# Will this change to a Trainium2 kernel pass its check?

The kernel runs 3 model parts in a row (unet, mamba780, pythia1b) on the 8 cores of one Trainium2 chip. It is written with Tile and Bass and kept as a source tree under src/, which a build step joins into one file. The check builds it, runs it in the instruction-level simulator with the race detector on, and compares the outputs with a reference. The source before the change passes.

## The change

~~~diff
--- a/src/common/consts.py
+++ b/src/common/consts.py
@@ -12,5 +12,5 @@
     p, f = np.arange(128)[:, None], np.arange(32)[None, :]
     sixteen = p % 16 == f
     halves = [(p < 96) & (f[:, :24] == p % 12 + 12 * h) for h in range(2)]
-    return np.concatenate([sixteen, *halves, p % 32 == f], axis=1).astype(np.float32)
+    return np.concatenate([sixteen, *halves], axis=1).astype(np.float32)
 
--- a/src/mamba/config.py
+++ b/src/mamba/config.py
@@ -6,7 +6,7 @@
 CHUNKS = 10
 EXTRA = 4
 FOLD = ((0, 10, 128), (1, 11, 96), (8, 12, 16), (9, 13, 16))
-SHARE = STATE // 8
+U, BC, WIDTH = 0, 384, 640
 EPS = 1e-5
 MASK = -(2.0**100)
 EIGHT = ("core_a", "core_b", "hbm")
--- a/src/mamba/conv.py
+++ b/src/mamba/conv.py
@@ -1,9 +1,7 @@
-from src.common.exchange import to_all
 from src.common.kernel import ACT, ALU
-from src.mamba.config import SHARE
+TAPS = (3, 4, 0, 1, 2)
 LEFT = 8
-BANK = (1, 3, 4, 5)
-READY = (4, 5, 6, 7)
+READY = (5, 6, 4, 7, 8)
 def pad(k):
     k.dve.memset(k.sb["gT24"][:], 0.0)
     k.dve.memset(k.sb["uS"][:, :, 0:LEFT], 0.0).then_inc(k.sem("mc.dv"), 1)
@@ -11,41 +9,17 @@
     v = k.dve
     v.wait_ge(k.sem("mn.dv"), 2)
     v.wait_ge(k.sem("mj.pe"), READY[x])
-    v.tensor_tensor(k.sb["uS"][:, x, LEFT : LEFT + 384], k.ps[BANK[x]][:, 0:384], k.sb["Rb"][:], ALU.mult).then_inc(k.sem("mc.dv"), 1)
+    v.tensor_tensor(k.sb["uS"][:, x, LEFT : LEFT + 384], k.ps[1 + x][:, 0:384], k.sb["Rb"][:], ALU.mult).then_inc(k.sem("mc.dv"), 1)
 def taps(k, x):
     pe, s = k.pe, k.sb
-    pe.wait_ge(k.sem("mc.dv"), 4 + x)
+    pe.wait_ge(k.sem("mc.dv"), 2 + x)
     for j in range(4):
         at = LEFT - 3 + j
-        mm = pe.matmul(k.ps[BANK[x]][:, 0:384], s["dg"][:, 4 * (x - 1) + j], s["uS"][:, x, at : at + 384], start=(j == 0), stop=(j == 3))
+        mm = pe.matmul(k.ps[1 + x][:, 0:384], s["dg"][:, 4 * TAPS[x] + j], s["uS"][:, x, at : at + 384], start=(j == 0), stop=(j == 3))
     mm.then_inc(k.sem("mc.pe"), 1)
 def activate(k, x):
     a, s = k.act, k.sb
+    out = s["putT"][:] if x == 0 else s["getT"][:] if x == 1 else s["valT"][:, x - 2]
     a.wait_ge(k.sem("mc.pe"), 1 + x)
-    a.activation(s["valT"][:, x - 1], k.ps[BANK[x]][:, 0:384], ACT.Silu).then_inc(k.sem("mc.ac"), 1)
-def share(k, bank):
-    pe, s = k.pe, k.sb
-    pe.wait_ge(k.sem("mc.dv"), 2)
-    for j in range(4):
-        at = LEFT - 3 + j
-        mm = pe.matmul(bank[0:32, 0:384], s["dpg"][:, j], s["uS"][:, 0, at : at + 384], start=(j == 0), stop=(j == 3), tile_position=(0, 0))
-    mm.then_inc(k.sem("mc.pe"), 1)
-def share_send(k, bank):
-    s, a, v, ac, dv = k.sb, k.act, k.dve, k.sem("mc.ac"), k.sem("mc.dv")
-    x, e, m = bank[0:32, 0:384], s["pga"][:], s["pgm"][:]
-    a.wait_ge(k.sem("mc.pe"), 1)
-    a.activation(e, x, ACT.Abs).then_inc(ac, 1)
-    a.wait_ge(ac, 1)
-    a.activation(e, e, ACT.Exp, scale=-1.0).then_inc(ac, 1)
-    a.wait_ge(ac, 2)
-    a.activation(e, e, ACT.Ln, bias=1.0).then_inc(ac, 1)
-    v.wait_ge(ac, 3)
-    v.scalar_tensor_tensor(m, x, 0.0, e, ALU.min, ALU.subtract).then_inc(dv, 1)
-    a.wait_ge(dv, 3)
-    a.activation(m, m, ACT.Exp).then_inc(ac, 1)
-    v.wait_ge(ac, 4)
-    v.tensor_tensor(s["pgs"][:], x, m, ALU.mult).then_inc(dv, 1)
-    k.pool.wait_ge(dv, 4)
-    for b, name in enumerate(("putT", "getT")):
-        to_all(k, s[name][:], s["pgs"][b : 2 * SHARE : 2, :], "R c t -> S (R c) t", k.sem("mq.in"), k.sem("mg.l"))
+    a.activation(out, k.ps[1 + x][:, 0:384], ACT.Silu).then_inc(k.sem("mc.ac"), 1)
 
--- a/src/mamba/gate.py
+++ b/src/mamba/gate.py
@@ -3,7 +3,7 @@
 from src.mamba.config import MINE
 from src.mamba.ssd import CARRIED_DV, INSIDE
 def silu(k, c, bank):
-    k.act.wait_ge(k.sem("mj.pe"), 10 - c)
+    k.act.wait_ge(k.sem("mj.pe"), 11 - c)
     k.act.activation(k.sb["sz"][:, c], bank[:, 0:MINE], ACT.Silu, scale=k.sb["rst"][:, c : c + 1]).then_inc(k.sem("mg.ac"), 1)
 def gate(k, c, bank):
     s, v, a = k.sb, k.dve, k.act
--- a/src/mamba/plan.py
+++ b/src/mamba/plan.py
@@ -1,11 +1,11 @@
 from concourse import bass
 from src.common.arena import pack
 from src.common.kernel import BF, F32, P
-from src.mamba.config import CH, CHUNKS, EXTRA, HEADS, INNER, LAST, MINE, ROWS, SHARE, STATE
+from src.mamba.config import BC, CH, CHUNKS, EXTRA, HEADS, LAST, MINE, ROWS, U, WIDTH
 from src.unet.plan import LOADS as UNET_LOADS
 KC = CHUNKS + EXTRA
 PLAN = pack("CONST", 4096, [("tri", (P, 128), F32), ("ones_f", (P, 128), F32), ("mask4", (P, 512), BF), ("mask_f", (P, 512), F32)])
-PLAN += pack("MW", 0, [("wu", (P, KC, MINE), BF), ("wz", (P, KC, MINE), BF), ("wpg", (P, KC, 2 * SHARE), BF), ("wpi", (P, CHUNKS, 2 * SHARE), BF), ("wdt", (P, KC, HEADS), BF)])
+PLAN += pack("MW", 0, [("wub", (P, KC, WIDTH), BF), ("wz", (P, KC, MINE), BF), ("wdt", (P, KC, HEADS), BF)])
 PLAN += pack("CONST", 1632, [("tri_bf", (P, 128), BF), ("dah", (P, 18), BF), ("dal", (P, 18), BF), ("gT24", (P, 3, 32), BF)])
 PLAN += pack("MO", 0, [("wor", (P, 3, CH), BF)])
 PLAN += pack("UG", 0, [("rx", (ROWS, 3, CH), BF), ("r24", (96, 2, CH), BF), ("link", (P, 384), BF), ("put2", (P, 2, 128), BF), ("pb", (P, 2, CH), BF),
@@ -15,25 +15,24 @@
 PLAN += pack("UA", 6400, [
     ("E", (P, 18, 128), BF), ("vald", (P, 3, MINE), BF), ("vald2", (P, 2, MINE), BF), ("S1", (P, MINE), BF), ("S2", (P, MINE), BF),
     ("ysum", (P, 2, MINE), F32)])
-PLAN += pack("UA", 19456, [("wcol", (P, 10), BF), ("pick", (P, 112), BF)])
+PLAN += pack("UA", 19456, [("wcol", (P, 10), BF), ("pick", (P, 80), BF)])
 PLAN += pack("UA", 2560, [("xrow", (LAST, CH), BF), ("xres", (P, 12, LAST), BF)])
 PLAN += pack("MA", 0, [("sq", (P, CHUNKS, 384), BF)])
-PLAN += pack("MA", 0, [("pga", (32, 384), F32), ("pgm", (32, 384), F32)])
 PLAN += pack("MA", 0, [("sz", (P, 3, MINE), BF), ("mg", (P, 3, MINE), BF), ("gT", (P, 3, 384), BF), ("sqj", (P, MINE), BF)])
-PLAN += pack("MA", 7680, [("Rb", (P, 384), F32), ("uS", (P, 4, 392), BF), ("valT", (P, 3, 384), BF), ("putT", (P, 384), BF), ("getT", (P, 384), BF)])
+PLAN += pack("MA", 7680, [("Rb", (P, 384), F32), ("uS", (P, 5, 392), BF), ("valT", (P, 3, 384), BF), ("putT", (P, 384), BF), ("getT", (P, 384), BF)])
 PLAN += pack("MA", 16992, [
-    ("dg", (P, 12, 128), BF), ("dpg", (P, 4, 32), BF), ("dskip", (P, 3, 128), BF),
-    ("mvrow", (17, 128), BF), ("trow", (4, 512), BF), ("tpg", (4, 2 * SHARE), BF), ("brow3", (1, 18), BF), ("gcol", (P, 17), F32), ("tapc", (P, 16), F32), ("b18", (P, 18), F32), ("skc", (P, 3), F32), ("rst", (P, 3), F32),
+    ("dg", (P, 20, 128), BF), ("dskip", (P, 3, 128), BF), ("mvrow", (17, 128), BF), ("trow", (4, 640), BF), ("brow3", (1, 18), BF),
+    ("gcol", (P, 17), F32), ("tapc", (P, 20), F32), ("b18", (P, 18), F32), ("skc", (P, 3), F32), ("rst", (P, 3), F32),
     ("dx", (P, 18), F32), ("dl", (P, 18), F32), ("dt", (P, 18), F32), ("da", (P, 18), F32), ("na", (P, 6), F32), ("nrl", (P, 18), F32),
     ("tot", (P, 18), F32), ("er", (P, 18), F32), ("de", (P, 18), F32), ("et", (P, 18), F32), ("ssq", (P, 3), F32),
-    ("rs", (96, 3), F32), ("rs24", (24, 1), F32), ("pickx", (P, 112), F32),
+    ("rs", (96, 3), F32), ("rs24", (24, 1), F32), ("pickx", (P, 80), F32),
     ("f2", (P, 12), F32), ("f3", (P, 6), F32)])
 PLAN += pack("UG", 12288, [("pb2", (P, CH), BF)])
-PLAN += pack("MA", 16992, [("rxs", (96, 3, 512), BF)])
-PLAN += pack("MW", 23552, [("vald3", (P, MINE), BF), ("pgs", (32, 384), BF), ("p24", (96, 512), BF)])
+PLAN += pack("MA", 16992, [("rxs", (96, 3, 512), BF), ("vald3", (P, MINE), BF)])
+PLAN += pack("MA", 20992, [("p24", (96, 512), BF)])
 FIRST = UNET_LOADS
-L_U, L_UX, L_KP, L_Z, L_ZX, L_O = range(FIRST, FIRST + 6)
-LOADS = FIRST + 6
+L_U, L_UX, L_BC, L_BCX, L_KP, L_Z, L_ZX, L_O = range(FIRST, FIRST + 8)
+LOADS = FIRST + 8
 def _rows(dst, src):
     by = src.rearrange("(r q) n -> r q n", q=160)
     return [(dst[:, 0:8], src.rearrange("(r q) n -> q r n", q=160)[0:128])] + [(dst[:, 8 + h], by[:, 128 + h : 160 : 2]) for h in range(2)]
@@ -41,16 +40,12 @@
     last = src[1408:1440].rearrange("(c h) n -> c h n", h=2)
     return [(dst[:, 10], src[1280:1408]), (dst[0:96, 11], src[1440:1536]), (dst[0:16, 12:14], last)]
 def loads(k):
-    mine = k.ins["mamba780_w_u"][:, bass.ds(k.rank(k.sp) * MINE, MINE)]
-    return [[_rows(dst, src[0:1280]), _extra(dst, src)] for dst, src in ((k.sb["wu"], mine), (k.sb["wz"], k.ins["mamba780_w_z"]))]
-def shared(k, eng, x):
-    return [x[:, bass.ds(k.rank(eng) * SHARE + at, SHARE)] for at in (INNER, INNER + STATE)]
-def shared_loads(k):
+    wub, w = k.sb["wub"], {x: k.ins[f"mamba780_w_{x}"] for x in "zu"}
+    mine = w["u"][:, bass.ds(k.rank(k.sp) * MINE, MINE)]
     out = []
-    for b, src in enumerate(shared(k, k.pool, k.ins["mamba780_w_u"])):
-        dst = k.sb["wpg"][:, :, SHARE * b : SHARE * b + SHARE]
-        out += _rows(dst, src[0:1280]) + _extra(dst, src)
-    return out
+    for dst, src in ((wub[:, :, U:BC], mine), (wub[:, :, BC:WIDTH], w["u"][:, 3072:3328]), (k.sb["wz"], w["z"])):
+        out += [_rows(dst, src[0:1280]), _extra(dst, src)]
+    return out[:4], out[4:]
 def dt_loads(k):
     dst, src = k.sb["wdt"], k.ins["mamba780_w_dt"]
     return _rows(dst, src[0:1280]) + _extra(dst, src)
@@ -67,6 +62,6 @@
     out += [(r[12 + h : 13 + h, 0:16], g[1408 + h : 1440 : 2].unsqueeze(0), True) for h in range(2)]
     out += [(r[14:17, :], ins["g_o"].rearrange("(m p) -> m p", p=128), False)]
     mine = ins["taps"][:, bass.ds(k.rank(k.act) * MINE, MINE)]
-    out += [(s["trow"][:, 0:384], mine, False)] + [(s["tpg"][:, SHARE * b : SHARE * b + SHARE], x, False) for b, x in enumerate(shared(k, k.act, ins["taps"]))]
+    out += [(s["trow"][:, 0:384], mine, False), (s["trow"][:, 384:640], ins["taps"][:, 3072:3328], False)]
     return out + [(s["brow3"][:, 6 * i : 6 * i + 6], ins[x].unsqueeze(0), False) for i, x in enumerate(("dt_bias", "a_log", "skip"))]
 
--- a/src/mamba/prep.py
+++ b/src/mamba/prep.py
@@ -3,8 +3,8 @@
 from src.common.stream import loaded
 from src.common.turn import columns as turned, turn
 from src.mamba.config import FOLD, MASK
-from src.mamba.plan import L_U, L_UX, L_Z, L_ZX, vectors
-NVEC = 14
+from src.mamba.plan import L_BC, L_BCX, L_U, L_UX, L_Z, L_ZX, vectors
+NVEC = 13
 def columns_begin(k):
     k.dve.memset(k.sb["prow"][:], 0.0)
     k.dve.memset(k.sb["mvrow"][:], 0.0).then_inc(k.sem("mp.dv"), 1)
@@ -26,19 +26,15 @@
 def columns(k, bank):
     s, pe, v, tp, dv = k.sb, k.pe, k.dve, k.sem("mp.pe"), k.sem("mp.dv")
     b = bank[:].bitcast(BF)
-    v.wait_ge(k.sem("mp.ld"), 16 * (NVEC + 2))
-    four = s["tpg"][:].rearrange("j (b c) -> j c b", b=2).unsqueeze(1).to_broadcast([4, 4, 16, 2])
-    v.tensor_copy(s["trow"][:, 384:512].rearrange("j (g c b) -> j g c b", g=4, b=2), four).then_inc(k.sem("mp.t"), 1)
     pe.wait_ge(k.sem("mp.ld"), 16 * (NVEC + 2))
-    pe.wait_ge(k.sem("mp.t"), 1)
-    turn(k, [(b[:, 0:17], s["mvrow"][:]), *zip(turned(b[:, 32:48], 4, 4), turned(s["trow"][:], 4))])
+    turn(k, [(b[:, 0:17], s["mvrow"][:]), *zip(turned(b[:, 32:52], 5, 4), turned(s["trow"][:], 5))])
     pe.matmul(bank[:, 64:82], s["ones_bf"][0:1, :], s["brow3"][:]).then_inc(tp, 1)
     v.memset(s["wcol"][:], 1.0)
     v.wait_ge(tp, 1)
     v.wait_ge(k.sem("mp.pool"), 2)
     v.tensor_copy(s["mask4"][:], s["mask_f"][:]).then_inc(dv, 1)
     v.tensor_copy(s["gcol"][:], b[:, 0:17]).then_inc(dv, 1)
-    v.tensor_copy(s["tapc"][:], b[:, 32:48]).then_inc(dv, 1)
+    v.tensor_copy(s["tapc"][:], b[:, 32:52]).then_inc(dv, 1)
     v.tensor_copy(s["b18"][:], bank[:, 64:82]).then_inc(dv, 1)
     v.wait_ge(dv, 5)
     v.tensor_copy(s["skc"][0:64, :], s["b18"][0:64, 12:18:2])
@@ -52,9 +48,8 @@
 def diagonals(k):
     s, v = k.sb, k.dve
     v.wait_ge(k.sem("mp.dv"), 7)
-    for i in range(16):
-        out, ones = (s["dg"][:, i], s["eye_bf"][:]) if i < 12 else (s["dpg"][:, i - 12], s["pick"][:, 80:112])
-        v.tensor_scalar(out, ones, s["tapc"][:, i : i + 1], None, ALU.mult)
+    for i in range(20):
+        v.tensor_scalar(s["dg"][:, i], s["eye_bf"][:], s["tapc"][:, i : i + 1], None, ALU.mult)
     for m in range(3):
         mm = v.tensor_scalar(s["dskip"][:, m], s["eye_bf"][:], s["skc"][:, m : m + 1], None, ALU.mult)
     mm.then_inc(k.sem("mp.dv"), 1)
@@ -66,28 +61,25 @@
             eng.tensor_scalar(w[:, ch], w[:, ch], col, None, ALU.mult).then_inc(done, 1)
         else:
             eng.activation(w[:, ch], w[:, ch], ACT.Identity, scale=col).then_inc(done, 1)
-def repeated(k, w, src):
+def repeated(k, name):
+    w = k.sb[name]
     for ch, x, rows in FOLD:
-        k.dve.scalar_tensor_tensor(w[0:rows, ch], src[0:rows, x], k.sb["gcol"][0:rows, x : x + 1], w[0:rows, ch], ALU.mult, ALU.add).then_inc(k.sem("mp.w"), 1)
+        k.dve.scalar_tensor_tensor(w[0:rows, ch], w[0:rows, x], k.sb["gcol"][0:rows, x : x + 1], w[0:rows, ch], ALU.mult, ALU.add).then_inc(k.sem("mp.w"), 1)
 def gains(k):
-    for eng, loads in ((k.dve, (L_U, L_UX)), (k.act, (L_Z, L_ZX))):
+    for eng, loads in ((k.dve, (L_U, L_UX, L_BC, L_BCX)), (k.act, (L_Z, L_ZX))):
         for i in loads:
             eng.wait_ge(*loaded(k, i))
     k.act.wait_ge(k.sem("mp.dv"), 3)
-    scaled(k, k.dve, "wu", range(10))
+    scaled(k, k.dve, "wub", range(10))
     scaled(k, k.act, "wz", range(10))
     k.dve.wait_ge(k.sem("mp.w"), 10)
-    repeated(k, k.sb["wu"], k.sb["wu"])
+    repeated(k, "wub")
 def late_gains(k):
-    s, v, gain = k.sb, k.dve, k.sb["gcol"][:, 0:10].unsqueeze(2)
-    turned = s["wpg"][:].rearrange("p k (b c) -> p k c b", b=2)
-    pairs = s["wpi"][:].rearrange("p k (c b) -> p k c b", b=2)
-    gain4 = gain.unsqueeze(3).to_broadcast([128, 10, 16, 2])
-    v.wait_ge(k.sem("w.dt"), 16 * 18)
-    for at, w, src, g in ((15, s["wdt"], s["wdt"], gain.to_broadcast([128, 10, 6])), (20, pairs, turned, gain4)):
-        v.tensor_tensor(w[:, 0:10], src[:, 0:10], g, ALU.mult).then_inc(k.sem("mp.w"), 1)
-        v.wait_ge(k.sem("mp.w"), at)
-        repeated(k, w, src)
+    v, w = k.dve, k.sb["wdt"][:, 0:10]
+    v.wait_ge(k.sem("w.dt"), 16 * 6)
+    v.tensor_tensor(w, w, k.sb["gcol"][:, 0:10].unsqueeze(2).to_broadcast([128, 10, 6]), ALU.mult).then_inc(k.sem("mp.w"), 1)
+    v.wait_ge(k.sem("mp.w"), 15)
+    repeated(k, "wdt")
     v.wait_ge(k.sem("mp.wa"), 10)
-    repeated(k, k.sb["wz"], k.sb["wz"])
+    repeated(k, "wz")
 
--- a/src/mamba/proj.py
+++ b/src/mamba/proj.py
@@ -1,31 +1,26 @@
 from src.common.exchange import arrival
-from src.common.project import pieces, whole
-from src.mamba.config import CHUNKS, MINE
+from src.common.project import ALL, pieces, whole
+from src.mamba.config import BC, MINE, U
 from src.mamba.norm import GATHER
-def first(k, bank, aside):
-    y, w = k.sb["yT"], k.sb["wu"]
+def first(k, banks, aside):
+    y, w = k.sb["yT"], k.sb["wub"]
     k.pe.wait_ge(k.sem("mp.w"), 14)
     pieces(k, GATHER, 48, 256, 384, [
-        (bank, lambda ch, at=at: w[:, ch, at : at + 128], lambda ch, a, b: y[:, ch, a:b], k.sem("mj.pe")) for at in (0,)], (1, aside))
+        (bank, lambda ch, at=at: w[:, ch, at : at + 128], lambda ch, a, b: y[:, ch, a:b], k.sem("mj.pe")) for bank, at in zip(banks, (U, BC, BC + 128))], (2, aside))
 def dt(k, bank):
     y, w = k.sb["yT"], k.sb["wdt"]
     for piece, value in (("F", 96), ("B", 48)):
         k.pe.wait_ge(arrival(k, GATHER, piece), value)
-    k.pe.wait_ge(k.sem("mp.w"), 19)
+    k.pe.wait_ge(k.sem("mp.w"), 23)
     for i in range(3):
         whole(k, bank[:, 6 * i : 6 * i + 6], lambda ch: y[:, ch, 128 * i : 128 * i + 128], lambda ch: w[:, ch], k.sem("mj.pe"))
-def group(k, bank):
-    k.pe.wait_ge(k.sem("mp.w"), 24)
-    for ch in range(CHUNKS):
-        g = ch % 4
-        mm = k.pe.matmul(bank[32 * g : 32 * g + 32, 0:384], k.sb["wpi"][:, ch], k.sb["yT"][:, ch],
-                         start=(ch < 4), stop=(ch > 5), tile_position=(0, 32 * g))
-    mm.then_inc(k.sem("mj.pe"), 1)
 def channels(k, bank, at):
-    whole(k, bank[:, 0:384], lambda ch: k.sb["wu"][:, ch, at : at + 128], lambda ch: k.sb["yT"][:, ch], k.sem("mj.pe"))
-def gate(k, bank, i, sem, value):
+    whole(k, bank[:, 0:384], lambda ch: k.sb["wub"][:, ch, U + at : U + at + 128], lambda ch: k.sb["yT"][:, ch], k.sem("mj.pe"))
+def gate(k, bank, i, sem, value, chunks=ALL):
     y, w = k.sb["yT"], k.sb["wz"]
     k.pe.wait_ge(k.sem(sem), value)
-    k.pe.wait_ge(k.sem("mp.w"), 28)
-    whole(k, bank[:, 0:MINE], lambda ch: y[:, ch, 128 * i : 128 * i + 128], lambda ch: w[:, ch], k.sem("mj.pe"))
+    for ch in chunks:
+        mm = k.pe.matmul(bank[:, 0:MINE], y[:, ch, 128 * i : 128 * i + 128], w[:, ch], start=(ch == 0), stop=(ch == 9))
+    if 9 in chunks:
+        mm.then_inc(k.sem("mj.pe"), 1)
 
--- a/src/mamba/rows.py
+++ b/src/mamba/rows.py
@@ -19,7 +19,7 @@
 def squares_begin(k):
     k.pool.memset(k.sb["ssr"][:], 1.0)
 def spread_begin(k):
-    k.pool.wait_ge(k.sem("mc.pe"), 4)
+    k.pool.wait_ge(k.sem("mc.pe"), 5)
     k.pool.memset(k.sb["rxs"][:], 0.0).then_inc(k.sem("mr.rz"), 1)
 def squares_send(k):
     k.pool.wait_ge(k.sem("mg.sq"), 3)
--- a/src/mamba/ssd.py
+++ b/src/mamba/ssd.py
@@ -1,15 +1,15 @@
 from src.common.kernel import ALU, BF
 from src.mamba.config import HEAD, HEADS, MINE
-INSIDE, CARRIED_PE, CARRIED_DV = {2: 5, 1: 9, 0: 10}, {2: 6, 1: 8}, {2: 6, 1: 9}
-FIRST_DV = {2: 4, 1: 11, 0: 13}
-STATE_DV, STATE_PE, COPIED_DV = {2: 3, 1: 7}, {2: 4, 1: 7}, {2: 5, 1: 8}
+INSIDE, CARRIED_PE, CARRIED_DV = {2: 5, 1: 9, 0: 10}, {2: 6, 1: 8}, {2: 8, 1: 11}
+FIRST_DV = {2: 6, 1: 12, 0: 13}
+STATE_DV, STATE_PE, COPIED_DV = {2: 5, 1: 9}, {2: 4, 1: 7}, {2: 7, 1: 10}
 def heads(ap):
     return ap.rearrange("p (h e) -> p h e", h=HEADS)
 def over(col, c, n):
     return col[:, HEADS * c : HEADS * c + HEADS].unsqueeze(2).to_broadcast([128, HEADS, n])
 def link(k, bank):
     s, pe, a, v = k.sb, k.pe, k.act, k.dve
-    pe.wait_ge(k.sem("mq.in"), 32)
+    pe.wait_ge(k.sem("mc.ac"), 2)
     for c in range(3):
         t = slice(128 * c, 128 * c + 128)
         mm = pe.matmul(bank[:, t], s["putT"][:, t], s["getT"][:, t])
@@ -18,15 +18,13 @@
     a.copy(s["link"][:], bank[:, 0:384]).then_inc(k.sem("ms.ac"), 1)
     v.wait_ge(k.sem("ms.ac"), 1)
     v.wait_ge(k.sem("mf.ac"), 18)
-    linked(k, 2)
-def linked(k, c):
-    e = k.sb["E"][:, 6 * c : 6 * c + 6]
-    k.dve.tensor_tensor(e, e, k.sb["link"][:, 128 * c : 128 * c + 128].unsqueeze(1).to_broadcast([128, HEADS, 128]), ALU.mult).then_inc(k.sem("ms.dv"), 1)
+    for c in (2, 1, 0):
+        e = s["E"][:, 6 * c : 6 * c + 6]
+        v.tensor_tensor(e, e, s["link"][:, 128 * c : 128 * c + 128].unsqueeze(1).to_broadcast([128, HEADS, 128]), ALU.mult).then_inc(k.sem("ms.dv"), 1)
 def turn(k):
     s, pe, sp = k.sb, k.pe, k.sem("ms.pe")
     b4, b5, eye = k.ps[4][:].bitcast(BF), k.ps[5][:].bitcast(BF), s["eye_bf"]
-    pe.wait_ge(k.sem("mc.ac"), 7)
-    pe.wait_ge(k.sem("mq.in"), 32)
+    pe.wait_ge(k.sem("mc.ac"), 5)
     for c in range(3):
         for m in range(3):
             dst = (b4[:, 512 * c : 512 * c + 384] if c < 2 else b5[:, 0:384])[:, 128 * m : 128 * m + 128]
@@ -51,7 +49,6 @@
 def values1(k):
     k.dve.tensor_tensor(heads(k.sb["vald2"][:, 0]), turned(k, 0), over(k.sb["f2"], 0, HEAD), ALU.mult).then_inc(k.sem("ms.dv"), 1)
 def late_values(k, c):
-    linked(k, c)
     k.dve.tensor_tensor(heads(k.sb["vald"][:, c]), turned(k, c), over(k.sb["dt"], c, HEAD), ALU.mult).then_inc(k.sem("ms.dv"), 1)
 def state(k, n, bank):
     s, pe = k.sb, k.pe
--- a/src/schedule.py
+++ b/src/schedule.py
@@ -42,10 +42,9 @@
     conv.block3(k)
     after_gather(k, 2, k.sp)
     first, later = mamba.loads(k)
-    stream.issue(k, mamba.L_U, first + pythia.early(k) + later + mamba.output_loads(k))
+    stream.issue(k, mamba.L_U, first + pythia.early(k) + later)
     after_gather(k, 2, k.pool)
     stream.issue_by(k.pool, k.sem("w.dt"), mamba.dt_loads(k))
-    stream.issue_by(k.pool, k.sem("w.dt"), mamba.shared_loads(k))
     prep.columns(k, k.ps[7])
     prep.diagonals(k)
     warm(k, 24, k.ps[5])
@@ -61,9 +60,9 @@
     p_prep.keys(k, range(3, 6), (k.ps[0], k.ps[1]), k.ps[7])
 def mamba_stream(k, y0):
     after_gather(k, 4, k.sp)
-    stream.issue(k, pythia.L_VP, pythia.values(k) + pythia.key_value(k))
+    stream.issue(k, mamba.L_O, mamba.output_loads(k) + pythia.values(k) + pythia.key_value(k))
     output.own_rows(k, y0)
-    stream.issue(k, pythia.L_UP0, pythia.up(k, 0) + pythia.up(k, 1))
+    stream.issue(k, pythia.L_UP0, pythia.up(k, 0))
     rows.spread(k)
 def mamba_layer(k, y0):
     b = k.ps
@@ -72,41 +71,43 @@
     output.turn_rows(k, b[5])
     def aside(k):
         proj.dt(k, b[0])
-        proj.group(k, b[1])
         norm.sums(k, b[7])
-    proj.first(k, b[3], aside)
+    proj.first(k, (b[3], b[1], b[2]), aside)
     decay.steps(k, b[0])
     norm.spread(k, b[6])
-    m_conv.pad(k)
-    m_conv.scale(k, 0)
-    proj.channels(k, b[4], 128)
     decay.cumulate(k, b[0])
-    m_conv.share(k, b[2])
-    m_conv.share_send(k, b[2])
     decay.fades(k, 0, b[7], "mn.dv", 1)
     decay.fades(k, 1, b[0], "md.dv", 8)
     decay.fades(k, 2, b[6], "mn.dv", 2)
-    for x in (1, 2):
+    m_conv.pad(k)
+    for x in (0, 1, 2):
         m_conv.scale(k, x)
     decay.fades(k, 3, b[7], "mf.ac", 4)
     decay.fades(k, 4, b[0], "mf.ac", 8)
     decay.factors(k)
     load_table(k, SILU)
+    proj.channels(k, b[4], 128)
+    for x in (0, 1):
+        m_conv.taps(k, x)
+        m_conv.activate(k, x)
+    m_conv.scale(k, 3)
     k.pe.wait_ge(k.sem("un.y"), 4)
     proj.channels(k, b[5], 256)
-    m_conv.scale(k, 3)
+    m_conv.scale(k, 4)
+    k.pool.wait_ge(k.sem("mj.pe"), 6)
     rows.residual(k)
     output.send_rows(k, y0)
+    k.pe.wait_ge(k.sem("mf.ac"), 16)
+    ssd.link(k, b[7])
+    for x in (2, 3, 4):
+        m_conv.taps(k, x)
+        m_conv.activate(k, x)
     rows.spread_begin(k)
     rows.repeat(k)
-    for x in (1, 2, 3):
-        m_conv.taps(k, x)
-        m_conv.activate(k, x)
-    proj.gate(k, b[6], 2, "mf.ac", 12)
-    k.pe.wait_ge(k.sem("mf.ac"), 16)
-    ssd.link(k, b[7])
+    proj.gate(k, b[6], 2, "mf.ac", 12, range(0, 3))
+    ssd.turn(k)
+    proj.gate(k, b[6], 2, "mf.ac", 12, range(3, 10))
     gate.silu(k, 2, b[6])
-    ssd.turn(k)
     ssd.values(k)
     ssd.state(k, 2, b[0])
     ssd.state_copy(k, 2, b[0])
@@ -124,7 +125,7 @@
     ssd.carried_pe(k, 1, b[0])
     ssd.carried_dve(k, 1, b[0])
     ssd.late_values(k, 1)
-    proj.gate(k, b[3], 1, "ms.dv", 8)
+    proj.gate(k, b[3], 1, "ms.dv", 10)
     gate.silu(k, 1, b[3])
     ssd.inside(k, 1, b[5])
     ssd.late_values(k, 0)
@@ -135,7 +136,7 @@
     ssd.inside(k, 0, b[4])
     gate.turn(k, 1, b[3])
     gate.gate(k, 0, b[4])
-    rows.partial_pe(k, 0, b[0], (k.sem("ms.dv"), 9))
+    rows.partial_pe(k, 0, b[0], (k.sem("ms.dv"), 11))
     rows.copy(k, 0, b[0])
     gate.turn(k, 0, b[6])
     load_table(k, SQRT)
@@ -143,10 +144,9 @@
     p_prep.gains(k)
 def pythia_layer(k, y1):
     b = k.ps
-    k.sp.wait_ge(k.sem("mj.pe"), 10)
+    k.sp.wait_ge(k.sem("mj.pe"), 11)
     k.sp.wait_ge(k.sem("mg.r24"), 64)
-    k.sp.wait_ge(*sent(k, 6))
-    stream.issue(k, pythia.L_PO, pythia.out(k) + pythia.down(k, 0) + pythia.down(k, 1))
+    stream.issue(k, pythia.L_UP1, pythia.up(k, 1) + pythia.out(k) + pythia.down(k, 0) + pythia.down(k, 1))
     k.pe.wait_ge(k.sem("mg.t"), 4)
     m_output.sum24(k, b[6])
     rows.partial_pe(k, 1, b[7], (k.sem("mo.p24"), 1))
@@ -165,6 +165,8 @@
     rows.partial_pe(k, 5, b[3], (k.sem("mg.t"), 3))
     rows.copy(k, 5, b[3])
     rows.partial_send(k, 1)
+    rows.partial_pe(k, 6, b[7], rows.copied(k, 1))
+    rows.copy(k, 6, b[7])
     p_norm.affine(k, 0, "ha")
     p_norm.affine(k, 1, "hm")
     p_output.begin(k)
@@ -183,28 +185,26 @@
     ffn.up(k, b[0], range(4, 8))
     load_table(k, GELU)
     ffn.gelu(k, b[0])
-    for j, bank in ((0, b[2]), (1, b[7])):
-        rows.finish(k, j, bank, rows.copied(k, 5))
-        rows.send(k, y1[j], j)
+    for x, bank, y in ((7, b[2], 2), (8, b[5], 3)):
+        rows.partial_pe(k, x, bank, rows.copied(k, y))
+        rows.copy(k, x, bank)
+    rows.partial_send(k, 2)
     p_output.partial(k, b[1])
     p_output.send(k, b[1])
 def last_rows(k, y1):
     b = k.ps
-    for x, bank in ((6, b[0]), (7, b[3]), (8, b[4])):
-        rows.partial_pe(k, x, bank, (k.sem("pf.dv"), 1))
-        rows.copy(k, x, bank)
-    rows.partial_send(k, 2)
+    for j, bank in ((0, b[0]), (1, b[4]), (2, b[3])):
+        rows.finish(k, j, bank, (k.sem("pf.dv"), 1))
+        rows.send(k, y1[j], j)
     p_output.reduce_dve(k)
     rows.stored(k, 0)
     rows.stored(k, 1)
     p_output.rows(k, b[6])
-    rows.finish(k, 2, b[5])
-    rows.send(k, y1[2], 2)
     rows.stored(k, 2)
     k.pool.wait_ge(k.sem("po.y"), 16)
     for n in (3, 6):
         k.pool.wait_ge(*sent(k, n))
-    k.pool.wait_ge(k.sem("mg.l"), 16 * 8)
+    k.pool.wait_ge(k.sem("mg.l"), 16 * 6)
     k.pool.wait_ge(k.sem("mr.l"), 16 * 3)
     sends_done(k, 4)
 def store(k, out, dram):
~~~

## Review

The diff moves tiles in the MA and MW regions and renumbers many semaphore counts. In what order does src/schedule.py put the steps before the change, up to the Mamba layer?

~~~text
$ cat -n src/schedule.py | sed -n '1,80p'
1	from concourse import mybir
2	from src.common import arena, stream
3	from src.common.exchange import GAIN, arrival, on_rank0_wait, sends_done, sent
4	from src.common.kernel import BF
5	from src.common.warm import warm
6	from src.common.tables import EXP, GELU, SILU, SQRT, load_table
7	from src.mamba import conv as m_conv, decay, gate, norm, output as m_output, plan as mamba, prep, proj, rows, ssd
8	from src.pythia import attention as p_attention, ffn, norm as p_norm, output as p_output, plan as pythia, prep as p_prep, qkv as p_qkv
9	from src.unet import attention, conv, load, output, plan as unet
10	from src.unet.config import TAPS
11	def after_sends(k, n, *engs):
12	    for eng in engs:
13	        eng.wait_ge(*sent(k, n))
14	def after_gather(k, n, *engs):
15	    for eng in engs:
16	        eng.wait_ge(arrival(k, n, "B"), 16 * (n // 2 + 1))
17	def unet_layer(k):
18	    load.dmas(k)
19	    stream.issue(k, unet.L_C1, unet.taps(k, 1, TAPS[:2]))
20	    q, key = unet.query_key(k, "q"), unet.query_key(k, "k")
21	    load.turn(k)
22	    prep.columns_begin(k)
23	    rows.squares_begin(k)
24	    prep.masks(k)
25	    conv.block1(k)
26	    load.late_dmas(k)
27	    after_gather(k, 0, k.act)
28	    prep.dmas(k)
29	    warm(k, 27, k.ps[7])
30	    conv.convolve1(k)
31	    after_gather(k, 0, k.sp)
32	    stream.issue(k, unet.L_C2, unet.taps(k, 2, TAPS) + q[:1])
33	    conv.block2(k)
34	    after_sends(k, 1, k.sp, k.act)
35	    stream.issue(k, unet.L_K, key[:1] + q[1:] + key[1:])
36	    stream.issue_by(k.act, k.sem("w.v"), unet.value(k))
37	    stream.issue_by(k.act, k.sem("w.o"), unet.out(k))
38	    warm(k, 25, k.ps[0])
39	    conv.convolve2(k)
40	    after_sends(k, 1, k.pool)
41	    stream.issue_by(k.pool, k.sem("w.q"), pythia.query(k))
42	    conv.block3(k)
43	    after_gather(k, 2, k.sp)
44	    first, later = mamba.loads(k)
45	    stream.issue(k, mamba.L_U, first + pythia.early(k) + later + mamba.output_loads(k))
46	    after_gather(k, 2, k.pool)
47	    stream.issue_by(k.pool, k.sem("w.dt"), mamba.dt_loads(k))
48	    stream.issue_by(k.pool, k.sem("w.dt"), mamba.shared_loads(k))
49	    prep.columns(k, k.ps[7])
50	    prep.diagonals(k)
51	    warm(k, 24, k.ps[5])
52	    attention.run(k, p_prep.dmas)
53	    conv.send(k, 3, "gB")
54	    k.pe.wait_ge(k.sem("un.h"), 8)
55	    p_prep.keys(k, range(0, 3), (k.ps[4], k.ps[5]), k.ps[7])
56	    prep.gains(k)
57	    warm(k, 3, k.ps[7])
58	    output.project(k)
59	    prep.late_gains(k)
60	    p_prep.columns(k, k.ps[6])
61	    p_prep.keys(k, range(3, 6), (k.ps[0], k.ps[1]), k.ps[7])
62	def mamba_stream(k, y0):
63	    after_gather(k, 4, k.sp)
64	    stream.issue(k, pythia.L_VP, pythia.values(k) + pythia.key_value(k))
65	    output.own_rows(k, y0)
66	    stream.issue(k, pythia.L_UP0, pythia.up(k, 0) + pythia.up(k, 1))
67	    rows.spread(k)
68	def mamba_layer(k, y0):
69	    b = k.ps
70	    k.pe.wait_ge(k.sem("pk.ac"), 6)
71	    norm.squares(k)
72	    output.turn_rows(k, b[5])
73	    def aside(k):
74	        proj.dt(k, b[0])
75	        proj.group(k, b[1])
76	        norm.sums(k, b[7])
77	    proj.first(k, b[3], aside)
78	    decay.steps(k, b[0])
79	    norm.spread(k, b[6])
80	    m_conv.pad(k)
~~~

What follows in src/schedule.py from line 80 on, in the Mamba and Pythia layers?

~~~text
$ cat -n src/schedule.py | sed -n '80,159p'
80	    m_conv.pad(k)
81	    m_conv.scale(k, 0)
82	    proj.channels(k, b[4], 128)
83	    decay.cumulate(k, b[0])
84	    m_conv.share(k, b[2])
85	    m_conv.share_send(k, b[2])
86	    decay.fades(k, 0, b[7], "mn.dv", 1)
87	    decay.fades(k, 1, b[0], "md.dv", 8)
88	    decay.fades(k, 2, b[6], "mn.dv", 2)
89	    for x in (1, 2):
90	        m_conv.scale(k, x)
91	    decay.fades(k, 3, b[7], "mf.ac", 4)
92	    decay.fades(k, 4, b[0], "mf.ac", 8)
93	    decay.factors(k)
94	    load_table(k, SILU)
95	    k.pe.wait_ge(k.sem("un.y"), 4)
96	    proj.channels(k, b[5], 256)
97	    m_conv.scale(k, 3)
98	    rows.residual(k)
99	    output.send_rows(k, y0)
100	    rows.spread_begin(k)
101	    rows.repeat(k)
102	    for x in (1, 2, 3):
103	        m_conv.taps(k, x)
104	        m_conv.activate(k, x)
105	    proj.gate(k, b[6], 2, "mf.ac", 12)
106	    k.pe.wait_ge(k.sem("mf.ac"), 16)
107	    ssd.link(k, b[7])
108	    gate.silu(k, 2, b[6])
109	    ssd.turn(k)
110	    ssd.values(k)
111	    ssd.state(k, 2, b[0])
112	    ssd.state_copy(k, 2, b[0])
113	    ssd.inside(k, 2, b[1])
114	    ssd.carried_pe(k, 2, b[2])
115	    ssd.carried_dve(k, 2, b[2])
116	    gate.gate(k, 2, b[1])
117	    ssd.values1(k)
118	    gate.turn(k, 2, b[6])
119	    m_output.partial24(k, b[7])
120	    ssd.state(k, 1, b[3])
121	    ssd.state_copy(k, 1, b[3])
122	    k.pe.wait_ge(k.sem("mg.dv"), 1)
123	    m_output.residual_rows(k, b[1], b[2])
124	    ssd.carried_pe(k, 1, b[0])
125	    ssd.carried_dve(k, 1, b[0])
126	    ssd.late_values(k, 1)
127	    proj.gate(k, b[3], 1, "ms.dv", 8)
128	    gate.silu(k, 1, b[3])
129	    ssd.inside(k, 1, b[5])
130	    ssd.late_values(k, 0)
131	    gate.gate(k, 1, b[5])
132	    m_output.residual_turn(k, b[2])
133	    proj.gate(k, b[6], 0, "mg.t", 2)
134	    gate.silu(k, 0, b[6])
135	    ssd.inside(k, 0, b[4])
136	    gate.turn(k, 1, b[3])
137	    gate.gate(k, 0, b[4])
138	    rows.partial_pe(k, 0, b[0], (k.sem("ms.dv"), 9))
139	    rows.copy(k, 0, b[0])
140	    gate.turn(k, 0, b[6])
141	    load_table(k, SQRT)
142	    rows.squares_send(k)
143	    p_prep.gains(k)
144	def pythia_layer(k, y1):
145	    b = k.ps
146	    k.sp.wait_ge(k.sem("mj.pe"), 10)
147	    k.sp.wait_ge(k.sem("mg.r24"), 64)
148	    k.sp.wait_ge(*sent(k, 6))
149	    stream.issue(k, pythia.L_PO, pythia.out(k) + pythia.down(k, 0) + pythia.down(k, 1))
150	    k.pe.wait_ge(k.sem("mg.t"), 4)
151	    m_output.sum24(k, b[6])
152	    rows.partial_pe(k, 1, b[7], (k.sem("mo.p24"), 1))
153	    rows.copy(k, 1, b[7])
154	    rows.partial_pe(k, 2, b[2], (k.sem("mo.x"), 4))
155	    rows.copy(k, 2, b[2])
156	    rows.partial_send(k, 0)
157	    p_norm.mean(k, b[6][:, 312:336])
158	    rows.partial_pe(k, 3, b[5], (k.sem("mg.dv"), 2))
159	    rows.copy(k, 3, b[5])
~~~

The lines gave the order of the Mamba layer and the start of the Pythia layer; in the change ssd.link moves before the last three sets of taps, the channels call for 128 moves after the SILU table load, and a Pool wait is put before rows.residual. Which byte offsets and row types does src/mamba/plan.py give to the MW, MA, MO and UA tiles before the change?

~~~text
$ cat -n src/mamba/plan.py | sed -n '1,71p'
1	from concourse import bass
2	from src.common.arena import pack
3	from src.common.kernel import BF, F32, P
4	from src.mamba.config import CH, CHUNKS, EXTRA, HEADS, INNER, LAST, MINE, ROWS, SHARE, STATE
5	from src.unet.plan import LOADS as UNET_LOADS
6	KC = CHUNKS + EXTRA
7	PLAN = pack("CONST", 4096, [("tri", (P, 128), F32), ("ones_f", (P, 128), F32), ("mask4", (P, 512), BF), ("mask_f", (P, 512), F32)])
8	PLAN += pack("MW", 0, [("wu", (P, KC, MINE), BF), ("wz", (P, KC, MINE), BF), ("wpg", (P, KC, 2 * SHARE), BF), ("wpi", (P, CHUNKS, 2 * SHARE), BF), ("wdt", (P, KC, HEADS), BF)])
9	PLAN += pack("CONST", 1632, [("tri_bf", (P, 128), BF), ("dah", (P, 18), BF), ("dal", (P, 18), BF), ("gT24", (P, 3, 32), BF)])
10	PLAN += pack("MO", 0, [("wor", (P, 3, CH), BF)])
11	PLAN += pack("UG", 0, [("rx", (ROWS, 3, CH), BF), ("r24", (96, 2, CH), BF), ("link", (P, 384), BF), ("put2", (P, 2, 128), BF), ("pb", (P, 2, CH), BF),
12	                       ("ssg24", (LAST, 8), F32), ("ssr", (96, 8, 3), F32)])
13	PLAN += pack("UG", 9216, [("yb", (P, 3, 512), BF)])
14	PLAN += pack("MA", 7680, [("rb", (P, 3, CH), BF)])
15	PLAN += pack("UA", 6400, [
16	    ("E", (P, 18, 128), BF), ("vald", (P, 3, MINE), BF), ("vald2", (P, 2, MINE), BF), ("S1", (P, MINE), BF), ("S2", (P, MINE), BF),
17	    ("ysum", (P, 2, MINE), F32)])
18	PLAN += pack("UA", 19456, [("wcol", (P, 10), BF), ("pick", (P, 112), BF)])
19	PLAN += pack("UA", 2560, [("xrow", (LAST, CH), BF), ("xres", (P, 12, LAST), BF)])
20	PLAN += pack("MA", 0, [("sq", (P, CHUNKS, 384), BF)])
21	PLAN += pack("MA", 0, [("pga", (32, 384), F32), ("pgm", (32, 384), F32)])
22	PLAN += pack("MA", 0, [("sz", (P, 3, MINE), BF), ("mg", (P, 3, MINE), BF), ("gT", (P, 3, 384), BF), ("sqj", (P, MINE), BF)])
23	PLAN += pack("MA", 7680, [("Rb", (P, 384), F32), ("uS", (P, 4, 392), BF), ("valT", (P, 3, 384), BF), ("putT", (P, 384), BF), ("getT", (P, 384), BF)])
24	PLAN += pack("MA", 16992, [
25	    ("dg", (P, 12, 128), BF), ("dpg", (P, 4, 32), BF), ("dskip", (P, 3, 128), BF),
26	    ("mvrow", (17, 128), BF), ("trow", (4, 512), BF), ("tpg", (4, 2 * SHARE), BF), ("brow3", (1, 18), BF), ("gcol", (P, 17), F32), ("tapc", (P, 16), F32), ("b18", (P, 18), F32), ("skc", (P, 3), F32), ("rst", (P, 3), F32),
27	    ("dx", (P, 18), F32), ("dl", (P, 18), F32), ("dt", (P, 18), F32), ("da", (P, 18), F32), ("na", (P, 6), F32), ("nrl", (P, 18), F32),
28	    ("tot", (P, 18), F32), ("er", (P, 18), F32), ("de", (P, 18), F32), ("et", (P, 18), F32), ("ssq", (P, 3), F32),
29	    ("rs", (96, 3), F32), ("rs24", (24, 1), F32), ("pickx", (P, 112), F32),
30	    ("f2", (P, 12), F32), ("f3", (P, 6), F32)])
31	PLAN += pack("UG", 12288, [("pb2", (P, CH), BF)])
32	PLAN += pack("MA", 16992, [("rxs", (96, 3, 512), BF)])
33	PLAN += pack("MW", 23552, [("vald3", (P, MINE), BF), ("pgs", (32, 384), BF), ("p24", (96, 512), BF)])
34	FIRST = UNET_LOADS
35	L_U, L_UX, L_KP, L_Z, L_ZX, L_O = range(FIRST, FIRST + 6)
36	LOADS = FIRST + 6
37	def _rows(dst, src):
38	    by = src.rearrange("(r q) n -> r q n", q=160)
39	    return [(dst[:, 0:8], src.rearrange("(r q) n -> q r n", q=160)[0:128])] + [(dst[:, 8 + h], by[:, 128 + h : 160 : 2]) for h in range(2)]
40	def _extra(dst, src):
41	    last = src[1408:1440].rearrange("(c h) n -> c h n", h=2)
42	    return [(dst[:, 10], src[1280:1408]), (dst[0:96, 11], src[1440:1536]), (dst[0:16, 12:14], last)]
43	def loads(k):
44	    mine = k.ins["mamba780_w_u"][:, bass.ds(k.rank(k.sp) * MINE, MINE)]
45	    return [[_rows(dst, src[0:1280]), _extra(dst, src)] for dst, src in ((k.sb["wu"], mine), (k.sb["wz"], k.ins["mamba780_w_z"]))]
46	def shared(k, eng, x):
47	    return [x[:, bass.ds(k.rank(eng) * SHARE + at, SHARE)] for at in (INNER, INNER + STATE)]
48	def shared_loads(k):
49	    out = []
50	    for b, src in enumerate(shared(k, k.pool, k.ins["mamba780_w_u"])):
51	        dst = k.sb["wpg"][:, :, SHARE * b : SHARE * b + SHARE]
52	        out += _rows(dst, src[0:1280]) + _extra(dst, src)
53	    return out
54	def dt_loads(k):
55	    dst, src = k.sb["wdt"], k.ins["mamba780_w_dt"]
56	    return _rows(dst, src[0:1280]) + _extra(dst, src)
57	def output_loads(k):
58	    by = k.ins["mamba780_w_o"].rearrange("(m p) n -> p m n", p=128)
59	    return [[(k.sb["wor"][:, m], by[:, m]) for m in range(3)]]
60	def vectors(k):
61	    s, ins = k.sb, {x: k.ins[f"mamba780_{x}"] for x in ("g_a", "taps", "dt_bias", "a_log", "skip", "g_o")}
62	    g, r = ins["g_a"], s["mvrow"]
63	    by = g[0:1280].rearrange("(r q) -> r q", q=160)
64	    out = [(r[0:8, :], by[:, 0:128], False)]
65	    out += [(r[8 + h : 9 + h, :].rearrange("o (r c) -> o r c", r=8), by[:, 128 + h : 160 : 2].unsqueeze(0), True) for h in range(2)]
66	    out += [(r[10:11, :], g[1280:1408].unsqueeze(0), False), (r[11:12, 0:96], g[1440:1536].unsqueeze(0), False)]
67	    out += [(r[12 + h : 13 + h, 0:16], g[1408 + h : 1440 : 2].unsqueeze(0), True) for h in range(2)]
68	    out += [(r[14:17, :], ins["g_o"].rearrange("(m p) -> m p", p=128), False)]
69	    mine = ins["taps"][:, bass.ds(k.rank(k.act) * MINE, MINE)]
70	    out += [(s["trow"][:, 0:384], mine, False)] + [(s["tpg"][:, SHARE * b : SHARE * b + SHARE], x, False) for b, x in enumerate(shared(k, k.act, ins["taps"]))]
71	    return out + [(s["brow3"][:, 6 * i : 6 * i + 6], ins[x].unsqueeze(0), False) for i, x in enumerate(("dt_bias", "a_log", "skip"))]
~~~

How does src/common/arena.py turn a region name and an offset into an address?

~~~text
$ cat -n src/common/arena.py | sed -n '1,37p'
1	from contextlib import contextmanager
2	from src.common.kernel import BF, F32, P
3	BASE, END = 16640, 229344
4	SIZES = dict(CONST=8192, UW=33280, UG=23040, UA=19968, MO=9216, PK=49152, MA=27648, MW=29696, YT=7680, SPARE=4832)
5	START, _at = {}, BASE
6	for _name, _size in SIZES.items():
7	    START[_name] = _at
8	    _at += _size
9	assert _at <= END and not any(x % 256 for x in START.values()), START
10	def pack(region, byte, tensors):
11	    rows = []
12	    for name, shape, dtype in tensors:
13	        size = 2 if dtype == BF else 4
14	        for n in shape[1:]:
15	            size *= n
16	        rows.append((name, shape, dtype, region, byte))
17	        byte += (size + 31) // 32 * 32
18	    assert byte <= SIZES[region], (region, name, byte)
19	    return rows
20	def place(k, plan):
21	    for name, shape, dtype, region, byte in plan:
22	        k.sb[name] = k.nc.alloc_sbuf_tensor_at(name, list(shape), dtype, offset=START[region] + byte)
23	def banks(k):
24	    for i in range(8):
25	        k.ps[i] = k.nc.alloc_psum_tensor(f"bank{i}", [P, 512], F32)
26	@contextmanager
27	def section(k, name, ready=(), engines=("pe", "act", "dve", "pool", "sp")):
28	    k.sb.touched, k.ps.touched, done = frozenset(), frozenset(), {}
29	    with k.tc.tile_critical(name=name, done=done):
30	        yield
31	        tiles = [t[:] for t in (*(k.sb[n] for n in sorted(k.sb.touched)), *(k.ps[i] for i in sorted(k.ps.touched)))]
32	        for e in engines:
33	            fin = k.sem(f"{name}.{e}")
34	            getattr(k, e).nop().then_inc(fin, 1)
35	            done[(fin, 1)] = tiles
36	        for sem, tensors in ready:
37	            done[(k.sem(sem), 1)] = [t[:] for t in tensors]
~~~

Which Unet tiles does src/unet/plan.py place, at which offsets, and how many loads does it number?

~~~text
$ cat -n src/unet/plan.py | sed -n '1,74p'
1	from concourse import bass
2	from src.common.kernel import BF, F32, P
3	from src.unet.config import CHUNKS, MINE, POS
4	PLAN = [
5	    ("eye", (P, 128), F32, "CONST", 0),
6	    ("groups", (P, 512), BF, "CONST", 512),
7	    ("groups_f", (P, 512), F32, "UA", 14944),
8	    ("eye_bf", (P, 128), BF, "CONST", 2560),
9	    ("ones_bf", (P, 128), BF, "CONST", 2816),
10	    ("wc1", (P, CHUNKS, 3, MINE), BF, "UW", 0),
11	    ("wc2", (P, CHUNKS, 3, MINE), BF, "UW", 9600),
12	    ("wq", (P, CHUNKS, 192), BF, "UW", 19200),
13	    ("wk", (P, CHUNKS, 192), BF, "UW", 23040),
14	    ("wv", (P, CHUNKS, MINE), BF, "UW", 26880),
15	    ("wo", (P, CHUNKS, MINE), BF, "UW", 30080),
16	    ("gA", (P, CHUNKS, POS), BF, "UG", 0),
17	    ("gB", (P, CHUNKS, POS), BF, "UG", 10240),
18	    ("xt", (P, 4, MINE), BF, "UA", 0),
19	    ("x0", (P, 512), BF, "UA", 1280),
20	    ("x1", (P, 128), BF, "UA", 2304),
21	    ("xn0", (P, 512), F32, "UA", 2560),
22	    ("xn1", (P, 128), F32, "UA", 4608),
23	    ("h0", (P, 512), BF, "UA", 5120),
24	    ("h1", (P, 128), BF, "UA", 6144),
25	    ("vrow", (16, MINE), BF, "UA", 6400),
26	    ("vrow4", (16, 128), BF, "UA", 6720),
27	    ("vec", (P, 11, 2), F32, "UA", 6976),
28	    ("gn_st", (P, 12), F32, "UA", 7072),
29	    ("gn_mv", (P, 4), F32, "UA", 7136),
30	    ("gn_gm", (P, 4), F32, "UA", 7168),
31	    ("gn_hi", (P, 4), BF, "CONST", 1536),
32	    ("gn_lo", (P, 4), BF, "CONST", 1568),
33	    ("gn_ms", (P, 2), F32, "CONST", 1600),
34	    ("gn_sc", (P, 2), F32, "UA", 7200),
35	    ("gn_bi", (P, 2), F32, "UA", 7232),
36	    ("brow", (4, 128), BF, "UA", 7264),
37	    ("brv", (1, MINE), BF, "UA", 7520),
38	    ("bcol", (P, 4), F32, "UA", 7840),
39	    ("bvb", (P, MINE), F32, "UA", 7872),
40	    ("q0", (P, 512), BF, "UA", 8512),
41	    ("k0", (P, 512), BF, "UA", 9536),
42	    ("qs", (P, 256), BF, "UA", 10560),
43	    ("ks", (P, 512), BF, "UA", 11072),
44	    ("v0", (P, 4, MINE), BF, "UA", 12096),
45	    ("negm", (P, 3, 4), BF, "UA", 13376),
46	    ("mrow", (P, 512), BF, "UA", 13408),
47	    ("mrowc", (P, 256), BF, "UA", 14432),
48	    ("rec0", (P, 512), F32, "UA", 14944),
49	    ("rec1", (P, 128), F32, "UA", 16992),
50	    ("inv64", (P, 128), BF, "CONST", 3072),
51	    ("warm", (P, 512), BF, "MA", 26496),
52	    ("neghalf", (P, 128), F32, "CONST", 3456),
53	    ("pt", (P, 2, 4, 512), BF, "UG", 0),
54	    ("ptc", (P, 4, 512), BF, "MA", 12288),
55	    ("yT", (P, CHUNKS, 384), BF, "YT", 0),
56	]
57	L_C1, L_C2, L_Q, L_K, L_QS, L_KS = 0, 2, 5, 6, 7, 8
58	LOADS = 9
59	def _rows(dst, src):
60	    by = src.rearrange("(r q) n -> r q n", q=160)
61	    return [(dst[:, 0:8], src.rearrange("(r q) n -> q r n", q=160)[0:128])] + [(dst[:, 8 + h], by[:, 128 + h : 160 : 2]) for h in range(2)]
62	def taps(k, c, js):
63	    return [_rows(k.sb[f"wc{c}"][:, :, j], k.ins[f"unet_w_c{c}"][j]) for j in js]
64	def query_key(k, x):
65	    dst, src, odd = k.sb[f"w{x}"], k.ins[f"unet_w_{x}"], k.rank(k.sp) % 2
66	    return [_rows(dst[:, :, 0:128], src[:, bass.ds(odd * 192, 128)]), _rows(dst[:, :, 128:192], src[:, 128:192])]
67	def value(k):
68	    dst, src, odd = k.sb["wv"], k.ins["unet_w_v"], k.rank(k.act) % 2
69	    return _rows(dst[:, :, 0:128], src[:, bass.ds(odd * 192, 128)]) + _rows(dst[:, :, 128:160], src[:, bass.ds(odd * 32 + 128, 32)])
70	def out(k):
71	    src, wo = k.ins["unet_w_o"], k.sb["wo"]
72	    by = src.rearrange("(k q) n -> q k n", q=320)
73	    last = src.rearrange("(k q) n -> k q n", q=320)[:, 128:192].rearrange("k (x h) n -> k x (h n)", h=2)
74	    return [(wo[:, 0:8:2], by[0:128]), (wo[:, 1:8:2], by[192:320]), (wo[:, 8:10].rearrange("p h n -> p (h n)"), last)]
~~~

Which Pythia tiles does src/pythia/plan.py place and how are its loads numbered?

~~~text
$ cat -n src/pythia/plan.py | sed -n '1,43p'
1	from src.common.arena import pack
2	from src.common.kernel import BF, F32, P
3	from src.mamba.plan import L_KP, LOADS as MAMBA_LOADS
4	from src.pythia.config import CHUNKS, HEAD, NROWS, OWN, TOK, UP
5	PLAN = pack("PK", 0, [("kT", (P, 2, TOK, 128), BF), ("pwq", (P, CHUNKS, HEAD), BF), ("pwk", (P, CHUNKS, HEAD), BF), ("pwv", (P, CHUNKS, HEAD), BF),
6	                      ("vp", (P, TOK, HEAD), BF)])
7	PLAN += pack("MA", 0, [("kp", (P, TOK, HEAD), BF)])
8	PLAN += pack("UW", 0, [("wup", (P, CHUNKS, 128 * UP), BF)])
9	PLAN += [("wdown", (P, UP, 2048), BF, "MW", 0), ("pwo", (P, 2, 2048), BF, "MW", 32768)]
10	PLAN += pack("SPARE", 3584, [("prow", (NROWS, 128), BF), ("pcol", (P, NROWS), F32), ("rot", (64, 64), BF)])
11	PLAN += pack("UA", 1280, [("y2row", (TOK, 2048), BF)])
12	PLAN += pack("UA", 6400, [
13	    ("xT", (P, CHUNKS, TOK), BF), ("ha", (P, CHUNKS, TOK), BF), ("hm", (P, CHUNKS, TOK), BF), ("pgain", (P, 4, CHUNKS, TOK), BF), ("pt1", (P, CHUNKS, TOK), BF),
14	    ("xf", (P, OWN, TOK), F32), ("xsq", (P, OWN, TOK), BF), ("xh", (P, OWN, TOK), BF), ("rsb", (P, TOK), F32), ("lnm", (P, TOK), F32), ("lnr", (P, TOK), F32),
15	    ("dgs", (TOK, TOK), F32), ("qk", (P, 2, 2, TOK), BF), ("vT", (P, 2, TOK), F32), ("prod", (P, 2, TOK), F32), ("sS", (P, TOK), F32),
16	    ("pe1", (TOK, 130), BF), ("pT", (P, TOK), BF), ("dg2", (TOK, 2, TOK), F32), ("rp", (P, 2, TOK), F32), ("mixT", (P, 2, TOK), BF),
17	    ("upb", (P, UP, TOK), F32), ("hid", (P, UP, TOK), BF), ("eye8", (P, 128), BF)])
18	PLAN += pack("MA", 0, [("rv", (P, 8, 2 * TOK), F32), ("po", (P, CHUNKS, TOK), F32), ("ysl", (P, 2, TOK), F32),
19	                          ("y2s", (TOK, HEAD), BF), ("smx", (TOK, 4), F32)])
20	L_VP, L_WK, L_WV, L_UP0, L_UP1, L_PO, L_DN0, L_DN1 = range(MAMBA_LOADS, MAMBA_LOADS + 8)
21	def _thirds(dst, src, cuts):
22	    return [(dst[:, a:b], src[:, a:b]) for a, b in zip(cuts, cuts[1:])]
23	def _columns(dst, src, cuts):
24	    return [(dst[:, :, a:b], src[:, :, a:b]) for a, b in zip(cuts, cuts[1:])]
25	def _rows(x):
26	    return x.rearrange("(k p) n -> p k n", p=128)
27	def early(k):
28	    past = k.ins["pythia1b_k_past"].rearrange("b o s e -> s (b o) e")
29	    return [_thirds(k.sb["kp"], past, (0, 8, 16, 24))]
30	def query(k):
31	    return [(k.sb["pwq"][:], _rows(k.ins["pythia1b_w_q"]))]
32	def key_value(k):
33	    return [_thirds(k.sb[f"pw{x}"], _rows(k.ins[f"pythia1b_w_{x}"]), (0, 6, 11, 16)) for x in "kv"]
34	def values(k):
35	    return [_thirds(k.sb["vp"], k.ins["pythia1b_v_past"].rearrange("b o s e -> s (b o) e"), (0, 8, 16, 24))]
36	def up(k, half):
37	    chunks = slice(8 * half, 8 * half + 8)
38	    return [_columns(k.sb["wup"][:, chunks], _rows(k.ins["pythia1b_w_up"])[:, chunks], (0, 512, 768, 1024))]
39	def down(k, half):
40	    chunks = slice(4 * half, 4 * half + 4)
41	    return [_columns(k.sb["wdown"][:, chunks], _rows(k.ins["pythia1b_w_down"])[:, chunks], (0, 768, 1408, 2048))]
42	def out(k):
43	    return [_columns(k.sb["pwo"], _rows(k.ins["pythia1b_w_o"]), (0, 768, 1408, 2048))]
~~~

Which waits does src/mamba/ssd.py hold at its unchanged lines, and how do they fit the renumbered counts?

~~~text
$ cat -n src/mamba/ssd.py | sed -n '1,80p'
1	from src.common.kernel import ALU, BF
2	from src.mamba.config import HEAD, HEADS, MINE
3	INSIDE, CARRIED_PE, CARRIED_DV = {2: 5, 1: 9, 0: 10}, {2: 6, 1: 8}, {2: 6, 1: 9}
4	FIRST_DV = {2: 4, 1: 11, 0: 13}
5	STATE_DV, STATE_PE, COPIED_DV = {2: 3, 1: 7}, {2: 4, 1: 7}, {2: 5, 1: 8}
6	def heads(ap):
7	    return ap.rearrange("p (h e) -> p h e", h=HEADS)
8	def over(col, c, n):
9	    return col[:, HEADS * c : HEADS * c + HEADS].unsqueeze(2).to_broadcast([128, HEADS, n])
10	def link(k, bank):
11	    s, pe, a, v = k.sb, k.pe, k.act, k.dve
12	    pe.wait_ge(k.sem("mq.in"), 32)
13	    for c in range(3):
14	        t = slice(128 * c, 128 * c + 128)
15	        mm = pe.matmul(bank[:, t], s["putT"][:, t], s["getT"][:, t])
16	    mm.then_inc(k.sem("ms.pe"), 1)
17	    a.wait_ge(k.sem("ms.pe"), 1)
18	    a.copy(s["link"][:], bank[:, 0:384]).then_inc(k.sem("ms.ac"), 1)
19	    v.wait_ge(k.sem("ms.ac"), 1)
20	    v.wait_ge(k.sem("mf.ac"), 18)
21	    linked(k, 2)
22	def linked(k, c):
23	    e = k.sb["E"][:, 6 * c : 6 * c + 6]
24	    k.dve.tensor_tensor(e, e, k.sb["link"][:, 128 * c : 128 * c + 128].unsqueeze(1).to_broadcast([128, HEADS, 128]), ALU.mult).then_inc(k.sem("ms.dv"), 1)
25	def turn(k):
26	    s, pe, sp = k.sb, k.pe, k.sem("ms.pe")
27	    b4, b5, eye = k.ps[4][:].bitcast(BF), k.ps[5][:].bitcast(BF), s["eye_bf"]
28	    pe.wait_ge(k.sem("mc.ac"), 7)
29	    pe.wait_ge(k.sem("mq.in"), 32)
30	    for c in range(3):
31	        for m in range(3):
32	            dst = (b4[:, 512 * c : 512 * c + 384] if c < 2 else b5[:, 0:384])[:, 128 * m : 128 * m + 128]
33	            mm = pe.transpose(dst, s["valT"][:, m, 128 * c : 128 * c + 128], eye[:])
34	        if c == 1:
35	            mm.then_inc(sp, 1)
36	    for c in range(2):
37	        mm = pe.transpose(b5[:, 512 + 128 * c : 640 + 128 * c], s["putT"][:, 128 * c : 128 * c + 128], eye[:])
38	    mm.then_inc(sp, 1)
39	def turned(k, c):
40	    b4, b5 = k.ps[4][:].bitcast(BF), k.ps[5][:].bitcast(BF)
41	    return heads(b4[:, 512 * c : 512 * c + 384] if c < 2 else b5[:, 0:384])
42	def values(k):
43	    s, v, a, sp, dv = k.sb, k.dve, k.act, k.sem("ms.pe"), k.sem("ms.dv")
44	    a.wait_ge(sp, 3)
45	    a.copy(s["put2"][:].rearrange("p c n -> p (c n)"), k.ps[5][:].bitcast(BF)[:, 512:768]).then_inc(k.sem("ms.ac"), 1)
46	    v.wait_ge(sp, 2)
47	    v.tensor_tensor(heads(s["vald3"][:]), turned(k, 0), over(s["f3"], 0, HEAD), ALU.mult).then_inc(dv, 1)
48	    v.tensor_tensor(heads(s["vald2"][:, 1]), turned(k, 1), over(s["f2"], 1, HEAD), ALU.mult).then_inc(dv, 1)
49	    v.wait_ge(k.sem("ms.ac"), 2)
50	    v.tensor_tensor(heads(s["vald"][:, 2]), turned(k, 2), over(s["dt"], 2, HEAD), ALU.mult).then_inc(dv, 1)
51	def values1(k):
52	    k.dve.tensor_tensor(heads(k.sb["vald2"][:, 0]), turned(k, 0), over(k.sb["f2"], 0, HEAD), ALU.mult).then_inc(k.sem("ms.dv"), 1)
53	def late_values(k, c):
54	    linked(k, c)
55	    k.dve.tensor_tensor(heads(k.sb["vald"][:, c]), turned(k, c), over(k.sb["dt"], c, HEAD), ALU.mult).then_inc(k.sem("ms.dv"), 1)
56	def state(k, n, bank):
57	    s, pe = k.sb, k.pe
58	    pe.wait_ge(k.sem("ms.dv"), STATE_DV[n])
59	    pe.wait_ge(k.sem("ms.ac"), 2)
60	    terms = ((0, s["vald3"][:]), (1, s["vald2"][:, 1])) if n == 2 else ((0, s["vald2"][:, 0]),)
61	    for c, val in terms:
62	        mm = pe.matmul(bank[:, 0:MINE], s["put2"][:, c], val, start=(c == 0), stop=(c == n - 1))
63	    mm.then_inc(k.sem("ms.pe"), 1)
64	def state_copy(k, n, bank):
65	    k.dve.wait_ge(k.sem("ms.pe"), STATE_PE[n])
66	    k.dve.tensor_copy(k.sb[f"S{n}"][:], bank[:, 0:MINE]).then_inc(k.sem("ms.dv"), 1)
67	def inside(k, c, bank):
68	    s, pe = k.sb, k.pe
69	    pe.wait_ge(k.sem("ms.dv"), FIRST_DV[c])
70	    for m in range(3):
71	        pe.matmul(bank[:, 128 * m : 128 * m + 128], s["valT"][:, m, 128 * c : 128 * c + 128], s["dskip"][:, m], start=(m == 0), stop=False, skip_group_check=True)
72	    for h in range(HEADS):
73	        mm = pe.matmul(bank[:, HEAD * h : HEAD * h + HEAD], s["E"][:, 6 * c + h], s["vald"][:, c, HEAD * h : HEAD * h + HEAD],
74	                       start=False, stop=(h == HEADS - 1), skip_group_check=True)
75	    mm.then_inc(k.sem("ms.pe"), 1)
76	def carried_pe(k, c, bank):
77	    k.pe.wait_ge(k.sem("ms.dv"), COPIED_DV[c])
78	    k.pe.matmul(bank[:, 0:MINE], k.sb["getT"][:, 128 * c : 128 * c + 128], k.sb[f"S{c}"][:]).then_inc(k.sem("ms.pe"), 1)
79	def carried_dve(k, c, bank):
80	    k.dve.wait_ge(k.sem("ms.pe"), CARRIED_PE[c])
~~~

How do the functions of src/common/project.py count their increments and place the aside?

~~~text
$ cat -n src/common/project.py | sed -n '1,31p'
1	from src.common.exchange import arrival
2	ALL = range(10)
3	def pieces(k, n, value, cut, width, products, aside=None):
4	    def part(product, chunks, a, b, first, last):
5	        bank, lhs, rhs, done = product
6	        for ch in chunks:
7	            mm = k.pe.matmul(bank[:, a:b], lhs(ch), rhs(ch, a, b), start=(first and ch == 0), stop=(last and ch == 7), skip_group_check=True)
8	        if last and done is not None:
9	            mm.then_inc(done, 1)
10	    k.pe.wait_ge(arrival(k, n, "A"), value)
11	    for i, p in enumerate(products):
12	        if aside and aside[0] == i:
13	            aside[1](k)
14	        part(p, range(8), 0, cut, True, False)
15	    if aside and aside[0] == len(products):
16	        aside[1](k)
17	    k.pe.wait_ge(arrival(k, n, "F"), 2 * value)
18	    for p in products:
19	        part(p, (8, 9), 0, width, False, False)
20	    k.pe.wait_ge(arrival(k, n, "B"), value)
21	    for p in products:
22	        part(p, range(8), cut, width, False, True)
23	def whole(k, bank, lhs, rhs, done):
24	    for ch in ALL:
25	        mm = k.pe.matmul(bank, lhs(ch), rhs(ch), start=(ch == 0), stop=(ch == 9))
26	    mm.then_inc(done, 1)
27	def folded(k, bank, lhs, rhs, done):
28	    for ch in ALL:
29	        for j in range(4):
30	            mm = k.pe.matmul(bank[32 * j : 32 * j + 32, 0:128], lhs(ch), rhs(ch, j), start=(ch == 0), stop=(ch == 9), tile_position=(0, 32 * j))
31	    mm.then_inc(done, 1)
~~~

The Pythia plan places wdown from MW byte 0 and pwo at MW 32768. With the change p24 leaves MW for MA 20992, inside the bytes of dg (MA 16992, 20 times 256 bytes). Hazards: p24, vald3 and rxs over live dg; the dropped wait on send 6; counts of mj.pe, ms.dv, mc.ac, mg.l; banks 2, 5, 7. Who writes p24?

~~~text
$ cat -n src/mamba/output.py | sed -n '1,67p'
1	from src.common.exchange import to_all
2	from src.common.kernel import ALU, AXIS, BF
3	from src.common.roots import by_act
4	from src.common.stream import loaded
5	from src.common.turn import columns, turn
6	from src.mamba.config import EPS, INNER, LAST
7	from src.mamba.plan import L_O
8	def residual_rows(k, bank_a, bank_b):
9	    s, a = k.sb, k.act
10	    wide, fold, x = bank_a[:].bitcast(BF), bank_b[:].bitcast(BF), s["xrow"]
11	    rows = columns(wide[0:LAST], 8) + columns(fold[0:LAST], 2)
12	    turn(k, [(dst, s["yT"][:, ch, 384 - LAST : 384]) for ch, dst in enumerate(rows)]).then_inc(k.sem("mo.xp"), 1)
13	    by = x[:, 0:1280].rearrange("p (r q) -> p r q", q=160)
14	    a.wait_ge(k.sem("mo.xp"), 1)
15	    a.copy(by[:, :, 0:128], wide[0:LAST, 0:1024].rearrange("p (r q) -> p r q", q=128))
16	    for h in range(2):
17	        a.copy(by[:, :, 128 + h : 160 : 2], fold[0:LAST, 128 * h : 128 * h + 128].rearrange("p (r c) -> p r c", r=8)).then_inc(k.sem("mo.x"), 1)
18	    a.wait_ge(k.sem("mo.x"), 2)
19	    a.copy(x[:, 1280:1536], x[:, 0:256]).then_inc(k.sem("mo.x"), 1)
20	def residual_turn(k, bank):
21	    s, pe, a, x = k.sb, k.pe, k.act, k.sb["xrow"]
22	    turned = bank[:].bitcast(BF)[:, 0 : 12 * LAST]
23	    pe.wait_ge(k.sem("mo.x"), 3)
24	    turn(k, zip(columns(turned, 12, LAST), columns(x[:], 12))).then_inc(k.sem("mo.xp"), 1)
25	    a.wait_ge(k.sem("mo.xp"), 2)
26	    a.copy(s["xres"][:].rearrange("p c t -> p (c t)"), turned).then_inc(k.sem("mo.x"), 1)
27	def partial24(k, bank):
28	    s, pe, a, p = k.sb, k.pe, k.act, k.pool
29	    pe.wait_ge(*loaded(k, L_O))
30	    pe.wait_ge(k.sem("mg.t"), 1)
31	    for m in range(3):
32	        for n in range(3):
33	            mm = pe.matmul(bank[32 * n : 32 * n + 32, :], s["gT24"][:, m], s["wor"][:, m, 512 * n : 512 * n + 512], start=(m == 0), stop=(m == 2),
34	                           tile_position=(0, 32 * n))
35	    mm.then_inc(k.sem("mo.pe24"), 1)
36	    a.wait_ge(k.sem("mo.pe24"), 1)
37	    a.copy(s["p24"][:], bank[0:96, :]).then_inc(k.sem("mo.p24"), 1)
38	    here, sent = k.sem("mg.r24"), k.sem("agl0")
39	    p.wait_ge(k.sem("mg.sq"), 1)
40	    to_all(k, s["ssg24"][:].unsqueeze(2), s["ssq"][128 - LAST : 128, 2:3], "R p i -> S p R i", here, sent)
41	    p.wait_ge(k.sem("mo.p24"), 1)
42	    for n in range(3):
43	        to_all(k, s["r24"][:, :, 512 * n : 512 * n + 512], s["p24"][32 * n : 32 * n + LAST, :], "R (h a) c -> S (R a) h c", here, sent, h=2)
44	def sum24(k, bank):
45	    s, pe, v, dv = k.sb, k.pe, k.dve, k.sem("mo.dv24")
46	    bank_s = bank[:, 12 * LAST : 13 * LAST]
47	    pe.wait_ge(k.sem("mg.r24"), 64)
48	    for ch in range(12):
49	        for h in range(2):
50	            mm = pe.matmul(bank[:, LAST * ch : LAST * ch + LAST], s["r24"][:, h, 128 * ch : 128 * ch + 128], s["pick"][0:96, 32 + 24 * h : 56 + 24 * h],
51	                           start=(h == 0), stop=(h == 1))
52	    mm.then_inc(k.sem("mo.pe24"), 1)
53	    v.wait_ge(k.sem("mg.r24"), 64)
54	    v.tensor_reduce(s["rs24"][:], s["ssg24"][:], AXIS.X, ALU.add).then_inc(dv, 1)
55	    v.wait_ge(dv, 1)
56	    v.tensor_scalar(s["dgs"][:], s["eye"][0:LAST, 0:LAST], s["rs24"][:], None, ALU.mult).then_inc(dv, 1)
57	    pe.wait_ge(dv, 2)
58	    pe.matmul(bank_s, s["ones_f"][0:LAST, :], s["dgs"][:]).then_inc(k.sem("mo.pe24"), 1)
59	    v.wait_ge(k.sem("mo.pe24"), 3)
60	    v.tensor_scalar(s["rsb"][:], bank_s, 1.0 / INNER, EPS, ALU.mult, ALU.add).then_inc(dv, 1)
61	    by_act(k, s["rsb"][:], dv, 3, k.sem("mo.rs"), 1)
62	    v.wait_ge(dv, 4)
63	    y = bank[:, 0 : 12 * LAST].rearrange("p (c t) -> p c t", t=LAST)
64	    v.tensor_tensor(s["xf"][:], y, s["rsb"][:].unsqueeze(1).to_broadcast([128, 12, LAST]), ALU.mult).then_inc(dv, 1)
65	    v.wait_ge(dv, 5)
66	    v.wait_ge(k.sem("mo.x"), 4)
67	    v.tensor_tensor(s["xT"][:, 0:12], s["xf"][:], s["xres"][:], ALU.add).then_inc(dv, 1)
~~~

The plans give the offsets, and the change reorders the row blocks 6, 7, 8 and the finish steps. Which waits, counts and tiles do the row functions of src/mamba/rows.py use?

~~~text
$ cat -n src/mamba/rows.py | sed -n '1,78p'
1	from src.common.exchange import GAIN, deal, on_rank0_wait, to_rank0
2	from src.common.kernel import ALU, AXIS
3	from src.common.roots import by_pool
4	from src.mamba.config import CH, EPS, INNER, ROWS
5	BLOCKS = (2, 1, 0)
6	WHO = "daaaaaada"
7	def residual(k):
8	    s, p = k.sb, k.pool
9	    p.wait_ge(k.sem("un.y"), 4)
10	    deal(k, s["rx"][:, :, 0:1280], s["xt"][:, 0:3], "R (S a) i c -> S a i (R c)", k.sem("mr.x"), k.sem("mg.l"))
11	def repeat(k):
12	    k.pool.wait_ge(k.sem("mr.x"), 16)
13	    k.pool.tensor_copy(k.sb["rx"][:, :, 1280:CH], k.sb["rx"][:, :, 0:256]).then_inc(k.sem("mr.dup"), 1)
14	def spread(k):
15	    k.sp.wait_ge(k.sem("mr.dup"), 1)
16	    k.sp.wait_ge(k.sem("mr.rz"), 1)
17	    for n in range(3):
18	        k.sp.dma_start(out=k.sb["rxs"][32 * n : 32 * n + ROWS], in_=k.sb["rx"][:, :, 512 * n : 512 * n + 512]).then_inc(k.sem("mr.rx"), 16)
19	def squares_begin(k):
20	    k.pool.memset(k.sb["ssr"][:], 1.0)
21	def spread_begin(k):
22	    k.pool.wait_ge(k.sem("mc.pe"), 4)
23	    k.pool.memset(k.sb["rxs"][:], 0.0).then_inc(k.sem("mr.rz"), 1)
24	def squares_send(k):
25	    k.pool.wait_ge(k.sem("mg.sq"), 3)
26	    for n in range(3):
27	        deal(k, k.sb["ssr"][32 * n : 32 * n + ROWS], k.sb["ssq"][:], "R (S a) i -> S a R i", k.sem("mr.s"), k.sem("mg.l"))
28	def squares_scale(k):
29	    v, dv, rs = k.dve, k.sem("mr.dv"), k.sb["rs"][:]
30	    v.wait_ge(k.sem("mr.s"), 48)
31	    v.tensor_reduce(rs, k.sb["ssr"][:].rearrange("p r i -> p i r"), AXIS.X, ALU.add).then_inc(dv, 1)
32	    v.wait_ge(dv, 1)
33	    v.tensor_scalar(rs, rs, 1.0 / INNER, EPS, ALU.mult, ALU.add).then_inc(dv, 1)
34	    k.pool.wait_ge(dv, 2)
35	    by_pool(k, rs).then_inc(k.sem("mr.pool"), 1)
36	def copied(k, x):
37	    return k.sem(f"mr.e{WHO[x]}"), WHO[: x + 1].count(WHO[x])
38	def partial_pe(k, x, bank, *waits):
39	    s, pe, i, n = k.sb, k.pe, BLOCKS[x // 3], x % 3
40	    for wait in ((k.sem("mg.t"), 2 + x // 3), *waits):
41	        pe.wait_ge(*wait)
42	    for m in range(3):
43	        mm = pe.matmul(bank[:], s["gT"][:, m, 128 * i : 128 * i + 128], s["wor"][:, m, 512 * n : 512 * n + 512], start=(m == 0), stop=(m == 2))
44	    mm.then_inc(k.sem("mr.pe"), 1)
45	def copy(k, x, bank):
46	    j, n = x // 3, x % 3
47	    eng = {"a": k.act, "d": k.dve}[WHO[x]]
48	    dst = (k.sb["pb"][:, j] if j < 2 else k.sb["pb2"][:])[:, 512 * n : 512 * n + 512]
49	    eng.wait_ge(k.sem("mr.pe"), x + 1)
50	    (eng.copy if WHO[x] == "a" else eng.tensor_copy)(dst, bank[:]).then_inc(copied(k, x)[0], 1)
51	def partial_send(k, j):
52	    k.pool.wait_ge(k.sem("mr.s"), 48)
53	    for x in range(3 * j, 3 * j + 3):
54	        k.pool.wait_ge(*copied(k, x))
55	    src = k.sb["pb"][:, j] if j < 2 else k.sb["pb2"][:]
56	    deal(k, k.sb["rb"][:, BLOCKS[j]], src, "R (S a) c -> S (R a) c", k.sem(f"mr.r{j}"), k.sem("mr.l"))
57	def finish(k, j, bank, *waits):
58	    s, pe, v, i = k.sb, k.pe, k.dve, BLOCKS[j]
59	    for wait in ((k.sem(f"mr.r{j}"), 16), *waits):
60	        pe.wait_ge(*wait)
61	    for n in range(3):
62	        mm = pe.matmul(bank[32 * n : 32 * n + 32, :], s["pick"][:, 0:32], s["rb"][:, i, 512 * n : 512 * n + 512], tile_position=(0, 32 * n))
63	    mm.then_inc(k.sem("mr.fin"), 1)
64	    for wait in ((k.sem("mr.fin"), j + 1), (k.sem("mr.pool"), 1), (k.sem("mr.rx"), 48)):
65	        v.wait_ge(*wait)
66	    v.scalar_tensor_tensor(s["yb"][0:96, i], bank[0:96, :], s["rs"][:, i : i + 1], s["rxs"][:, i], ALU.mult, ALU.add).then_inc(k.sem("mr.y"), 1)
67	def send(k, dram, j):
68	    out = dram.rearrange("(s a) c -> s a c", s=8)
69	    def moves(r):
70	        return [(out[r, :, 512 * n : 512 * n + 512], k.sb["yb"][32 * n : 32 * n + ROWS, BLOCKS[j]]) for n in range(3)]
71	    k.pool.wait_ge(k.sem("mr.y"), j + 1)
72	    k.act.wait_ge(k.sem("mr.y"), j + 1)
73	    for dst, src in moves(0):
74	        k.act.dma_start(out=dst, in_=src).then_inc(k.sem(f"mo.own{j}"), 16)
75	    to_rank0(k, moves, f"mo.rows{j}")
76	def stored(k, j):
77	    k.pool.wait_ge(k.sem(f"mo.own{j}"), 48)
78	    on_rank0_wait(k, f"mo.rows{j}", GAIN, f"y1.{j}")
~~~

The lines close dg: vald3 (20064 to 20832) and p24 (20992 to 22016) follow the mc.ac 5 wait of ssd.turn, and rxs waits for mc.pe 5. Does unet/output.py read banks 1 and 2 before Mamba overwrites them, and when does gather 4 leave?

~~~text
$ cat -n src/unet/output.py | sed -n '1,31p'
1	from src.common.exchange import gather160, to_rank0
2	from src.common.kernel import ALU, BF
3	from src.common.project import folded, pieces
4	from src.common.turn import columns, turn
5	from src.unet.config import BO, CUT, MINE
6	def project(k):
7	    v, s, o, y, g, w, vec = k.dve, k.sb, k.sem("un.o"), k.sem("un.y"), k.sb["gB"], k.sb["wo"], k.sb["vec"]
8	    k.pe.wait_ge(k.sem("w.o"), 16 * 3)
9	    pieces(k, 3, 32, CUT, 512, [(k.ps[2], lambda ch: w[:, ch, 0:128], lambda ch, a, b: g[:, ch, a:b], o)])
10	    folded(k, k.ps[3], lambda ch: w[:, ch, 128:160], lambda ch, j: g[:, ch, 128 * j : 128 * j + 128], o)
11	    v.wait_ge(o, 1)
12	    v.scalar_tensor_tensor(s["x0"][:], k.ps[2][:], vec[:, BO, 0:1], s["xn0"][:], ALU.add, ALU.add).then_inc(y, 1)
13	    v.wait_ge(o, 2)
14	    v.scalar_tensor_tensor(s["x1"][:], k.ps[3][:, 0:128], vec[:, BO, 1:2], s["xn1"][:], ALU.add, ALU.add).then_inc(y, 1)
15	    gather160(k, 4, s["yT"], s["x0"][:, 0:384], s["x1"], CUT, y, 2)
16	def turn_rows(k, bank):
17	    pe, v, s, o, y = k.pe, k.dve, k.sb, k.sem("un.o"), k.sem("un.y")
18	    bank = bank[:].bitcast(BF)
19	    pe.wait_ge(y, 2)
20	    turn(k, zip(columns(bank, 5), [*columns(s["x0"][:], 4), s["x1"][:]])).then_inc(o, 1)
21	    v.wait_ge(o, 3)
22	    v.tensor_copy(s["xt"][:, :, 0:128], bank[:, 0:512].rearrange("p (i c) -> p i c", i=4)).then_inc(y, 1)
23	    v.tensor_copy(s["xt"][:, :, 128:160], bank[:, 512:640].rearrange("p (j c) -> p j c", j=4)).then_inc(y, 1)
24	def rows_view(dram):
25	    return dram.rearrange("(i p) c -> p i c", p=128)
26	def own_rows(k, dram):
27	    k.sp.wait_ge(k.sem("un.y"), 4)
28	    k.sp.dma_start(out=rows_view(dram)[:, :, 0:MINE], in_=k.sb["xt"][:]).then_inc(k.sem("un.own"), 16)
29	def send_rows(k, dram):
30	    k.pool.wait_ge(k.sem("un.y"), 4)
31	    to_rank0(k, lambda r: [(rows_view(dram)[:, :, MINE * r : MINE * r + MINE], k.sb["xt"][:])], "un.rows")
~~~

Which lines of the pythia folder wait for Mamba semaphores, name a load, or increment mg.l, agl0 or pf.dv?

~~~text
$ grep -rnE '"(m[a-z]\.[a-z0-9]+|agl0|agl1|w\.dt|pf\.[a-z]+|un\.[a-z]+)"|loaded\(|L_|pick|to_all|deal|gather160|k\.ps\[' src/pythia
src/pythia/norm.py:12:    pe.wait_ge(k.sem("mo.dv24"), 6)
src/pythia/norm.py:14:    k.act.wait_ge(k.sem("mo.dv24"), 6)
src/pythia/output.py:1:from src.common.exchange import deal, to_all
src/pythia/output.py:6:from src.pythia.plan import L_DN0, L_DN1, L_PO
src/pythia/output.py:16:    pe.wait_ge(ring(k, L_PO), TURN * (L_PO // RING + 1))
src/pythia/output.py:21:    for load in (L_DN0, L_DN1):
src/pythia/output.py:23:    pe.wait_ge(k.sem("pf.ac"), 1)
src/pythia/output.py:34:    deal(k, s["rv"][:], s["po"][:].rearrange("p c t -> p (c t)"), "R p (S f) -> S p R f", k.sem("po.r"), k.sem("mg.l"))
src/pythia/output.py:49:    to_all(k, s["y2row"][:], s["y2s"][:], "R p c -> S p (R c)", k.sem("po.y"), k.sem("mg.l"))
src/pythia/plan.py:3:from src.mamba.plan import L_KP, LOADS as MAMBA_LOADS
src/pythia/plan.py:20:L_VP, L_WK, L_WV, L_UP0, L_UP1, L_PO, L_DN0, L_DN1 = range(MAMBA_LOADS, MAMBA_LOADS + 8)
src/pythia/attention.py:4:from src.pythia.plan import L_VP
src/pythia/attention.py:50:    pe.wait_ge(ring(k, L_VP), TURN * (L_VP // RING + 1))
src/pythia/ffn.py:4:from src.pythia.plan import L_UP0, L_UP1
src/pythia/ffn.py:8:    for load in (L_UP0, L_UP1):
src/pythia/ffn.py:14:        mm.then_inc(k.sem("pf.pe"), 1)
src/pythia/ffn.py:17:    v.wait_ge(k.sem("pf.pe"), 1)
src/pythia/ffn.py:19:    v.tensor_tensor(s["upb"][:], bank[:, 0 : TOK * UP].rearrange("p (j t) -> p j t", t=TOK), bias, ALU.add).then_inc(k.sem("pf.dv"), 1)
src/pythia/ffn.py:20:    a.wait_ge(k.sem("pf.dv"), 1)
src/pythia/ffn.py:21:    a.activation(s["hid"][:], s["upb"][:], ACT.Gelu_apprx_tanh).then_inc(k.sem("pf.ac"), 1)
src/pythia/qkv.py:4:from src.pythia.plan import L_WK, L_WV
src/pythia/qkv.py:10:    pe.wait_ge(*((k.sem("w.q"), 16) if i == 0 else loaded(k, (L_WK, L_WV)[i - 1])))
src/pythia/prep.py:5:from src.pythia.plan import L_KP
src/pythia/prep.py:32:    pe.wait_ge(ring(k, L_KP), TURN * (L_KP // RING + 1))
~~~

The residual, the three squares and two Pythia sends leave mg.l with six in all. How does the run of the changed kernel come out? Simulator group tracking for the split gate in bank 6 was not read.

## Verdict

1. The change computes all 256 B and C channels on each core and drops the exchange over mq.in.
2. Memory: wub, wz and wdt end at 17920+10752+192=28864 of 29696. uS through getT end at 16992. vald3 (20064) and p24 (20992 to 22016) reuse dg. ssd.turn waits for mc.ac 5, hence mc.pe 5, before both writes; dskip starts at 22112. rxs waits for mc.pe 5.
3. SP loses the wait on send 6. wdown no longer covers p24, and mj.pe 11 follows the reads of weights and yT.
4. Weightiest risk: the remote rx write hits other cores' pt at UG 0. Pool formerly waited for mc.dv 4; now mj.pe 6 follows the full gather 4 arrival in pieces, which other cores send after attention.
5. Counts: mj.pe is dt 3, first 4 to 6, channels 7 and 8, gates 9 to 11. ms.dv is links 3, values 6, copy 7, carried 8, values1 9, copy 10, carried 11, late 12 and 13. NVEC is 8+2+3. w.dt is 96, mp.w is 23, mg.l is 1+3+2.
6. Banks: bank 2 follows gather 4; link in bank 7 follows mf.ac 16; row blocks 6 to 8 wait for the copies of banks 7, 2 and 5; finish waits for pf.dv 1.
7. Queues: L_O and L_UP1 keep index order, and no cycle was found. The open group in bank 6 stays unread in the libraries; likely harmless. The kernel likely passes.

Forecast: passes.

## The check

~~~text
tile_stack_unet_mamba780_pythia1b.py: 39 modules, 1902 lines
Relative error of output 0 in the simulator: 2.766e-03
Relative error of output 1 in the simulator: 4.553e-03
Relative error of output 2 in the simulator: 5.439e-03
1 passed
~~~

## What the pass rests on

The run passed, with relative errors up to 5.439e-03. The rx wait named as weightiest was overstated: un.y 2 already follows the gather 3 arrivals in src/unet/output.py line 9. The choice tested instead is the new count in spread_begin. Does Pool's memset of rxs race with the taps of x=4 once its wait is one lower?

The wait for mc.pe 5 in rows.spread_begin keeps Pool's memset of rxs (MA 16992 to 20064) behind the last taps. Those bytes are dg[0] to dg[11]. TAPS[4] is 2, so the fifth set of taps, x=4, reads dg[8] to dg[11]. With the old count 4, Pool may clear these diagonals while PE still reads them, and no other wait on Pool covers the fifth increment. The run should stop with a data race between the memset and a matmul of taps.

~~~diff
--- a/src/mamba/rows.py
+++ b/src/mamba/rows.py
@@ -19,7 +19,7 @@
 def squares_begin(k):
     k.pool.memset(k.sb["ssr"][:], 1.0)
 def spread_begin(k):
-    k.pool.wait_ge(k.sem("mc.pe"), 5)
+    k.pool.wait_ge(k.sem("mc.pe"), 4)
     k.pool.memset(k.sb["rxs"][:], 0.0).then_inc(k.sem("mr.rz"), 1)
 def squares_send(k):
     k.pool.wait_ge(k.sem("mg.sq"), 3)
~~~

The race detector likely reports a RaceCondition between Pool's memset of rxs and the PE matmuls of taps for x=4 that read dg[8] to dg[11], in the bytes from MA 19040 to 20064.

~~~text
tile_stack_unet_mamba780_pythia1b.py: 39 modules, 1902 lines
E   concourse.bass_interp.WorkerRaceCondition: Worker process crashed during simulation: 1 (exit code 1), 2 (exit code 1), 3 (exit code 1), 4 (exit code 1), 5 (exit code 1), 6 (exit code 1), 7 (exit code 1), 8 (exit code 1)
E   Worker 1 raised bass_rust.RaceCondition: Single-core race (core 0)
E   WRITE(timed_kernel/rxs_213) without proper synchronization with prior op READ(timed_kernel/dg_186) which is PE instruction #1022, but this WRITE is only synchronized with PE instructions through #1021.
E   Prior Instruction I-2316 :  PE Matmult wait:S[mc_dv]>=6 out=[dt.float32@bank5_set:[[512, 128], [1, 384]]] in=[dt.bfloat16@timed_kernel/uS_182_set+1573:[[1960, 128], [1, 384]], dt.bfloat16@timed_kernel/dg_186_set+1024:[[2560, 128], [1, 128]]] start_tensor_calc=True stop_tensor_calc=False tile_size=(128, 128) tile_position=(0, 0)  layer=timed_kernel
E   Current Instruction I-2323 :  PL Memset wait:S[mc_pe]>=4 out=[dt.bfloat16@timed_kernel/rxs_213_set:[[1536, 96], [1, 1536]]] mode=Const constant=0  update:S[mr_rz]++1 layer=timed_kernel
E   Prior READ AP: PhysicalAccessPattern(ap=[[2560, 128], [1, 128]], offset=1024, dtype=dt.bfloat16, dynamic_ap_info=None, memref='timed_kernel/dg_186', memsetref='timed_kernel/dg_186_set', shape_register=None, bass_ap=None)
E   Current WRITE AP: PhysicalAccessPattern(ap=[[1536, 96], [1, 1536]], offset=0, dtype=dt.bfloat16, dynamic_ap_info=None, memref='timed_kernel/rxs_213', memsetref='timed_kernel/rxs_213_set', shape_register=None, bass_ap=None)
E   Shadow view of prior READ:795
E   Shadow view of current WRITE:1610
E   Prior Instruction Traceback:
E     File "test_sim_stack_unet_mamba780_pythia1b.py", line 1161, in test_tile_stack_unet_mamba780_pythia1b
E       _rtest()
E     File "test_sim_stack_unet_mamba780_pythia1b.py", line 867, in test_tile_stack_unet_mamba780_pythia1b
E       _ret = tile_stack_unet_mamba780_pythia1b_kernel(tc, ins, outs)
E     File "src/main.py:9, in tile_stack_unet_mamba780_pythia1b_kernel
E       schedule__run(common_kernel__Kernel(tc, ins, outs))
E     File "src/schedule.py:224, in schedule__run
E       schedule__mamba_layer(k, y0)
E     File "src/schedule.py:103, in schedule__mamba_layer
E       mamba_conv__taps(k, x)
E     File "src/mamba/conv.py:18, in mamba_conv__taps
E       mm = pe.matmul(k.ps[1 + x][:, 0:384], s["dg"][:, 4 * mamba_conv__TAPS[x] + j], s["uS"][:, x, at : at + 384], start=(j == 0), stop=(j == 3))
E   Current Instruction Traceback:
E     File "test_sim_stack_unet_mamba780_pythia1b.py", line 1161, in test_tile_stack_unet_mamba780_pythia1b
E       _rtest()
E     File "test_sim_stack_unet_mamba780_pythia1b.py", line 867, in test_tile_stack_unet_mamba780_pythia1b
E       _ret = tile_stack_unet_mamba780_pythia1b_kernel(tc, ins, outs)
E     File "src/main.py:9, in tile_stack_unet_mamba780_pythia1b_kernel
E       schedule__run(common_kernel__Kernel(tc, ins, outs))
E     File "src/schedule.py:224, in schedule__run
E       schedule__mamba_layer(k, y0)
E     File "src/schedule.py:105, in schedule__mamba_layer
E       mamba_rows__spread_begin(k)
E     File "src/mamba/rows.py:23, in mamba_rows__spread_begin
E       k.pool.memset(k.sb["rxs"][:], 0.0).then_inc(k.sem("mr.rz"), 1)
E   caused by RuntimeError: in instruction I-2323: OpDebugInfo(OpDebugInfoData { op_name: None, tensorizer_id: None, filename: Some("tile_stack_unet_mamba780_pythia1b.py"), lineno: Some(843), bass_funcname: Some("mamba_rows__spread_begin"), kernel_name: Some("test_tile_stack_unet_mamba780_pythia1b:timed_kernel"), 
E   (The other workers' errors are in this exception's `raised`, and on stderr.)
1 failed
~~~

## Why

The changed kernel passed. In its src/mamba/plan.py, rxs starts at MA 16992 like dg and covers dg[0] to dg[11]. conv.taps increments mc.pe once per set, and the fifth set, x=4, reads dg[8] to dg[11]. In src/mamba/rows.py, spread_begin waits for mc.pe 5 before Pool clears rxs. With count 4 the run stopped with RaceCondition: the memset of rxs against a PE read of dg at element offset 1024. The runs do not isolate the other parts, such as the new places of vald3 and p24, the dropped SP wait on send 6, or Pool's wait for mj.pe 6.

To carry away: here the memset over dg held where its mc.pe count equalled all increments, four before the change and five after, and raced at one fewer in the changed kernel.

Read before the verdict: src/schedule.py:1-80, src/schedule.py:80-159, src/mamba/plan.py:1-71, src/common/arena.py:1-37, src/unet/plan.py:1-74, src/pythia/plan.py:1-43, src/mamba/ssd.py:1-80, src/common/project.py:1-31, src/mamba/output.py:1-67, src/mamba/rows.py:1-78, src/unet/output.py:1-31.
